# Will this change to a Trainium2 kernel pass its check?

The kernel runs 3 model parts in a row (internlm, longf, tinymoe) on the 8 cores of one Trainium2 chip. It is written with Tile and Bass and kept as a source tree under src/, which a build step joins into one file. The check builds it, runs it in the instruction-level simulator with the race detector on, and compares the outputs with a reference. The source before the change passes.

## The change

~~~diff
--- a/src/internlm/config.py
+++ b/src/internlm/config.py
@@ -13,12 +13,7 @@
 CHUNKS = 2
 ANGLE_PARTS = (range(1), range(1, TILES))
 READ = 768
-NEAR_COLUMNS = READ // 8
 FAR_COLUMNS = (WIDTH - READ) // 8
-BOTH = FAR_COLUMNS + NEAR_COLUMNS
-PACK = TILES * FAR_COLUMNS + NEAR_COLUMNS
 OWN = (TILES - 1) * ROWS
-BANK_OWNERS = 3
-def spot(i):
-    return slice(BOTH + (i - 1) * FAR_COLUMNS, BOTH + i * FAR_COLUMNS) if i else slice(0, BOTH)
+SPOT = 32
 
--- a/src/internlm/loads.py
+++ b/src/internlm/loads.py
@@ -1,7 +1,7 @@
 import concourse.bass as bass
 from src.common.stream import Load
 from src.common.types import P
-from src.internlm.config import ANGLE_PARTS, CHUNKS, READ, ROWS, STEPS, TILES, WEIGHTS
+from src.internlm.config import ANGLE_PARTS, CHUNKS, FAR_COLUMNS, QUERIES, READ, ROWS, STEPS, TILES, WEIGHTS
 def projection_loads(k, plan, c, weights):
     size = STEPS // CHUNKS
     for w in weights:
@@ -25,8 +25,13 @@
     yield from angle_loads(k, plan, 1)
     yield from x[3:]
 def output_loads(k, plan, core):
-    yield Load(plan.w_o, plan.w_o[:], k.ins["internlm_w_o"][:, :].rearrange("(g p) n -> p g n", p=P))
-    for i in range(1, TILES):
-        mine = plan.x_rows[(i - 1) * ROWS : i * ROWS, :]
+    w = k.ins["internlm_w_o"]
+    heads = w[bass.ds(core * (QUERIES * P), QUERIES * P), 0:READ].rearrange("(g p) n -> p g n", p=P)
+    yield Load(plan.w_near, plan.w_near[:], heads)
+    for i in range(TILES):
+        mine = plan.x_rows[i * ROWS : (i + 1) * ROWS, :]
         yield Load(plan.x_rows, mine, k.ins["internlm_x"][bass.ds(core * ROWS + i * P, ROWS), 0:READ])
+def far_loads(k, plan, core):
+    src = k.ins["internlm_w_o"][:, bass.ds(core * FAR_COLUMNS + READ, FAR_COLUMNS)].rearrange("(r g p) n -> p r g n", g=QUERIES, p=P)
+    yield Load(plan.w_far, plan.w_far[:], src, "gpsimd")
 
--- a/src/internlm/output.py
+++ b/src/internlm/output.py
@@ -1,64 +1,55 @@
 from src.common import rows
 from src.common.evac import copy
 from src.common.first import on_first
-from src.common.norms import add_parts
 from src.common.pe import chain
-from src.common.types import ALU, CORES, ENGINE, F32, P
-from src.internlm.config import BANK_OWNERS, BOTH, FAR_COLUMNS, NEAR_COLUMNS, OWN, QUERIES, READ, ROWS, TILES, spot
+from src.common.types import CORES, ENGINE, F32, P
+from src.internlm.config import FAR_COLUMNS, OWN, QUERIES, READ, ROWS, SPOT, TILES
 HALVES = rows.columns(0, READ, READ // 2)
-FAR, FIRST = slice(0, FAR_COLUMNS), slice(FAR_COLUMNS, BOTH)
-def share(k, banks, plan, i, columns):
-    bank = banks.take("share", [P, columns.stop - columns.start], F32)
-    chain(k.nc, bank[:], [(plan.mixed[i][:, g, :], plan.w_o[:, g, columns]) for g in range(QUERIES)])
-    return bank[:]
 def near_part(k, link, plan, i, engines=("act", "dve")):
     part = plan.near_part.take()
     for columns, engine in zip(HALVES, engines):
-        copy(k.nc, engine, part[:, columns], share(k, k.parts, plan, i, columns))
+        bank = k.parts.take("share", [P, READ // 2], F32)
+        chain(k.nc, bank[:], [(plan.mixed[i][:, g, :], plan.w_near[:, g, columns]) for g in range(QUERIES)])
+        copy(k.nc, engine, part[:, columns], bank[:])
     rows.scatter(link, plan.near_parts[i][:], part[:])
+def own_rows(plan, i):
+    return plan.y_rows[(i - 1) * SPOT : (i - 1) * SPOT + ROWS, :] if i else plan.y_first[:]
+def sum_rows(k, plan, i):
+    out, spot = own_rows(plan, i), slice((i - 1) * SPOT, (i - 1) * SPOT + ROWS) if i else slice(0, ROWS)
+    mine = k.consts.ident[: OWN + ROWS, i * ROWS : (i + 1) * ROWS]
+    for columns, engine in zip(HALVES, ("act", "dve")):
+        bank = k.flips.take("sums", [P, READ // 2], F32)[spot, :]
+        chain(k.nc, bank, [(mine, plan.x_rows[:, columns]), (k.consts.owners(), plan.near_parts[i][:, columns])])
+        copy(k.nc, engine, out[:, columns], bank)
 def near_sum(k, link, plan, i):
-    mine = k.consts.ident[:OWN, (i - 1) * ROWS : i * ROWS]
-    for columns, engine in zip(HALVES, ("act", "dve")):
-        bank = k.flips.take("sums", [ROWS, READ // 2], F32)
-        pairs = [(mine, plan.x_rows[:, columns]), (k.consts.owners(), plan.near_parts[i][:, columns])]
-        chain(k.nc, bank[:], pairs)
-        copy(k.nc, engine, plan.y_rows[i][:, columns], bank[:])
-    rows.gather(link, plan.y_near[i][:], plan.y_rows[i][:])
-def by_owners(columns, width, count):
-    for first in range(0, CORES, count):
-        owners = slice(first, min(first + count, CORES))
-        yield owners, slice(columns + owners.start * width, columns + owners.stop * width)
-def far_part(k, link, plan, i, engines=("act", "dve")):
-    part, n = plan.far_part.take(), 0
-    part = part[:] if i == 0 else part[:, :, FAR]
-    for width, first, count, mine in ((FAR_COLUMNS, READ, BANK_OWNERS, FAR), (NEAR_COLUMNS, 0, CORES // 2, FIRST))[: 2 if i == 0 else 1]:
-        for owners, columns in by_owners(first, width, count):
-            bank = share(k, k.parts if i == 1 else k.far, plan, i, columns)
-            copy(k.nc, engines[n % len(engines)], part[:, owners, mine], bank.rearrange("t (s c) -> t s c", c=width))
-            n += 1
-    link.scatter(plan.far_parts[i][:], part, "R t S c -> S t R c")
-def far_sum(k, plan, i):
-    out = plan.y_far[:, spot(i)]
-    add_parts(k.nc, out, plan.far_parts[i][:])
-    k.nc.vector.tensor_tensor(out, out, plan.x_far[:, spot(i)], ALU.add)
+    sum_rows(k, plan, i)
+    rows.gather(link, plan.y_near[i][:], own_rows(plan, i))
+def gather_heads(link, plan, i):
+    link.gather(plan.mix_all[i][:], plan.mixed[i][:], "R e g t -> S e R g t")
+def own_far(plan, i):
+    return plan.y_far[:, i * FAR_COLUMNS : (i + 1) * FAR_COLUMNS]
+def project_far(k, plan, i):
+    out = k.far.take("far", [P, FAR_COLUMNS], F32)
+    heads = [(plan.mix_all[i][:, r, g, :], plan.w_far[:, r, g, :]) for r in range(CORES) for g in range(QUERIES)]
+    chain(k.nc, out[:], [(k.consts.ident[:], own_far(plan, i)), *heads])
+    copy(k.nc, "act", own_far(plan, i), out[:])
 def send_far(link, plan):
-    plan.landed = link.to_first([plan.far[:, :, :]], [(lambda rank: plan.far[rank, :, :], plan.y_far[:])])
+    pairs = [(lambda rank: plan.far[rank, :, :], plan.y_far[:]), (lambda rank: plan.first[rank, :, :], plan.y_first[:])]
+    plan.landed = link.to_first([plan.far[:, :, :], plan.first[:, :, :]], pairs)
 def store_near(k, plan, tiles):
     def store():
         for i in tiles:
             k.nc.sync.dma_start(out=k.outs[0][i * P : (i + 1) * P, 0:READ], in_=plan.y_near[i][:])
     on_first(k.tc, store)
 def store_far(k, link, plan):
-    out, far = k.outs[0], plan.far[1:, :, :].rearrange("r p c -> p r c")
-    def others(rows, first, width):
-        return rows[:, first + width : first + CORES * width].rearrange("t (r c) -> t r c", c=width)
+    out, far, queue = k.outs[0], plan.far[1:, :, :].rearrange("r p c -> p r c"), k.nc.sync
     def store():
-        queue = k.nc.sync
+        own = plan.y_far[:].rearrange("p (i c) -> p i c", i=TILES)
+        queue.dma_start(out=out[:, READ : READ + FAR_COLUMNS].rearrange("(i p) c -> p i c", p=P), in_=own)
+        queue.dma_start(out=out[0:ROWS, 0:READ], in_=plan.y_first[:])
+        queue.dma_start(out=out[ROWS:P, 0:READ].rearrange("(r t) c -> r t c", t=ROWS), in_=plan.first[1:, :, :])
         for i in range(TILES):
-            tile = out[i * P : (i + 1) * P, :]
-            at = spot(i).start
-            for first, width, at in ((READ, FAR_COLUMNS, at), (0, NEAR_COLUMNS, at + FAR_COLUMNS))[: 1 if i else 2]:
-                queue.dma_start(out=tile[:, first : first + width], in_=plan.y_far[:, at : at + width])
-                queue.dma_start(out=others(tile, first, width), in_=far[:, :, at : at + width])
+            others = out[i * P : (i + 1) * P, READ + FAR_COLUMNS :].rearrange("t (r c) -> t r c", c=FAR_COLUMNS)
+            queue.dma_start(out=others, in_=far[:, :, i * FAR_COLUMNS : (i + 1) * FAR_COLUMNS])
     link.collect([plan.landed], store, ENGINE.SP)
 
--- a/src/internlm/plan.py
+++ b/src/internlm/plan.py
@@ -3,12 +3,10 @@
 from src.common.types import BF16, CORES, F32, P
 from src.internlm.config import (
     ANGLE_PARTS,
-    BOTH,
     CHUNKS,
     FAR_COLUMNS,
     HEAD,
     OWN,
-    PACK,
     QUERIES,
     READ,
     ROWS,
@@ -29,24 +27,26 @@
                 name, width = WEIGHTS[w]
                 self.w[c][w] = s.take(name, [P, STEPS // CHUNKS, width], BF16, "load-attn2")
         self.xT = Ring(a, "xT", [P, STEPS, P], BF16, A, 2, "attn1")
-        s = k.area(GATHERED, D + 36_864)
-        self.near_parts = {i: s.take("near_parts", [P, READ], BF16, "load-attn2") for i in tiles if i}
-        self.far_parts = [s.take("far_parts", [P, CORES, FAR_COLUMNS if i else BOTH], BF16, "load-crit2") for i in tiles]
-        self.w_o = s.take("w_o", [P, QUERIES, WIDTH], BF16, "load-crit2")
+        self.mix_all = [a.sbuf("mix_all", [P, CORES, QUERIES, P], BF16, GATHERED + 4096 * i, "load-crit2") for i in tiles]
+        s = k.area(D + 28_672, D + 36_864)
+        self.w_far = s.take("w_far", [P, CORES, QUERIES, FAR_COLUMNS], BF16, "load-crit2")
+        self.w_near = s.take("w_near", [P, QUERIES, READ], BF16, "load-crit2")
         s = k.area(Y_ALL, Y_ALL + 20_480)
         self.y_near = {i: s.take("y_near", [P, READ], BF16, "load-attn2") for i in tiles if i}
-        self.y_rows = {i: s.take("y_rows", [ROWS, READ], BF16, "attn1-ffn2") for i in tiles if i}
-        self.x_rows = s.take("x_rows", [OWN, READ], BF16, "load-attn2")
-        self.x_far = s.take("x_far", [P, PACK], BF16, "load-moe")
-        self.y_far = s.take("y_far", [P, PACK], BF16, "crit2-moe")
-        self.far = k.nc.dram_tensor("far", [CORES, P, PACK], BF16)
+        self.near_parts = {i: s.take("near_parts", [P, READ], BF16, "load-attn2") for i in tiles if i}
+        self.near_part = s.ring("near_part", [P, READ], BF16, 2, "attn1-attn2")
+        self.x_rows = s.take("x_rows", [OWN + ROWS, READ], BF16, "load-moe")
+        self.y_rows = s.take("y_rows", [P, READ], BF16, "attn1-ffn2")
+        self.y_far = s.take("y_far", [P, TILES * FAR_COLUMNS], BF16, "load-moe")
+        self.far = k.nc.dram_tensor("far", [CORES, P, TILES * FAR_COLUMNS], BF16)
+        self.first = k.nc.dram_tensor("first", [CORES, ROWS, READ], BF16)
+        self.near_parts[0] = a.sbuf("first_parts", [P, READ], BF16, GATHERED + 16_384, "moe")
+        self.y_first = a.sbuf("y_first", [ROWS, READ], BF16, GATHERED + 17_920, "moe")
         self.first_xT = a.sbuf("first_xT", [P, STEPS, P], BF16, A + 8192, "attn1-attn2")
-        self.near_part = s.ring("near_part", [P, READ], BF16, 2, "attn1-attn2")
         self.junk = Ring(a, "junk", [P, WIDTH], BF16, A + 24_576, 1, "load-attn1")
         self.xg = Ring(a, "xg", [P, WIDTH], BF16, A + 28_672, 2, "load-attn1")
         self.gain = a.sbuf("gain", [P, WIDTH], BF16, B + 25_600, "load-attn1")
         self.gain_row = a.sbuf("gain_row", [1, WIDTH], BF16, B + 29_696, "load")
-        self.far_part = Ring(a, "far_part", [P, CORES, BOTH], BF16, B + 25_600, 2, "proj1-attn2")
         s = k.area(WORK, WORK_END)
         self.angles = [
             [s.take(name, [P, len(part), HEAD // 2], BF16, "load-attn1") for name in ("cos", "sin")] for part in ANGLE_PARTS
--- a/src/internlm/tokens.py
+++ b/src/internlm/tokens.py
@@ -3,7 +3,7 @@
 from src.common.norms import inverse_root, mean_square
 from src.common.pe import flip
 from src.common.types import ALU, BF16, F32, P
-from src.internlm.config import EPS, FAR_COLUMNS, NEAR_COLUMNS, READ, STEPS, WIDTH, spot
+from src.internlm.config import EPS, FAR_COLUMNS, READ, STEPS, WIDTH
 HALF = STEPS // 2
 def spread_gain(k, plan):
     size = WIDTH // 4
@@ -25,10 +25,8 @@
     roots(k, plan, i, core)
 def roots(k, plan, i, core):
     inverse_root(k.nc, plan.root[:, i : i + 1], plan.mean_square[:, i : i + 1], EPS, k.consts.half[:])
-    mine = plan.x_far[:, spot(i)]
-    k.nc.gpsimd.tensor_copy(mine[:, :FAR_COLUMNS], plan.x[i][:, bass.ds(core * FAR_COLUMNS + READ, FAR_COLUMNS)])
-    if i == 0:
-        k.nc.gpsimd.tensor_copy(mine[:, FAR_COLUMNS:], plan.x[i][:, bass.ds(core * NEAR_COLUMNS, NEAR_COLUMNS)])
+    mine = plan.y_far[:, i * FAR_COLUMNS : (i + 1) * FAR_COLUMNS]
+    k.nc.gpsimd.tensor_copy(mine, plan.x[i][:, bass.ds(core * FAR_COLUMNS + READ, FAR_COLUMNS)])
 def flip_tokens(k, plan, i):
     xT = plan.flipped[i] = plan.xT.take() if i else plan.first_xT
     blocks = plan.scaled[i][:].rearrange("t (p s) -> t s p", s=STEPS)
--- a/src/longf/loads.py
+++ b/src/longf/loads.py
@@ -1,6 +1,7 @@
 import concourse.bass as bass
 from src.common.stream import Load
 from src.common.types import P
+from src.internlm.output import own_rows
 from src.longf.config import FIRST_TILE, HALF, HEAD, HEADS, NORMS, OWN, ROW_DOWN, ROW_NORMS, ROW_O, ROW_QKV, ROWS_A_TILE, TILES, WORKERS
 HEAD_COLUMNS = HEADS * HEAD
 def by_step(src):
@@ -27,6 +28,6 @@
     for j in range(TILES):
         for h in range(2):
             at = h * OWN + j * ROWS_A_TILE
-            rows = before.y_rows[FIRST_TILE + j][:, h * HALF : (h + 1) * HALF]
+            rows = own_rows(before, FIRST_TILE + j)[:, h * HALF : (h + 1) * HALF]
             k.nc.sync.dma_start(out=plan.x_own[at : at + ROWS_A_TILE, :], in_=rows)
 
--- a/src/longf/plan.py
+++ b/src/longf/plan.py
@@ -60,11 +60,10 @@
         self.y = s.take("y2", [P, HALF], BF16, "ffn2-out")
         s = k.area(WEIGHTS2 + 4608, WEIGHTS2 + 13_824)
         self.part = [s.take("part2", [P, CORES, STEPS // 2, OWN], BF16, "moe") for _ in range(2)]
-        s = k.area(GATHERED, GATHERED + 6144)
+        s = k.area(GATHERED + 4096, GATHERED + 16_384)
         self.midT_all = s.take("mid2T_all", [P, CORES, STEPS, OWN], BF16, "ffn2")
-        s = k.area(D + 34_816, D + 36_864)
+        self.parts = [s.take("parts2", [P, CORES, STEPS // 2 * OWN], BF16, "ffn2") for _ in range(2)]
+        s = k.area(GATHERED + 19_456, GATHERED + 20_480)
         self.x_own = s.take("x2_own", [P, HALF], BF16, "ffn2")
         self.eighth = s.take("b_down_eighth", [P, STEPS], F32, "ffn2")
-        s = k.area(D + 28_672, D + 36_864)
-        self.parts = [s.take("parts2", [P, CORES, STEPS // 2 * OWN], BF16, "ffn2") for _ in range(2)]
 
--- a/src/main.py
+++ b/src/main.py
@@ -5,7 +5,7 @@
     columns = ("internlm_w_q", "internlm_w_k", "internlm_w_v", "longf_w_up", "tinymoe_gates")
     experts = ("tinymoe_w_gate", "tinymoe_w_up", "tinymoe_w_down")
     spec = {name: (None, EIGHT) for name in columns} | {name: (EIGHT, None, None) for name in experts}
-    return spec | {"internlm_w_o": (EIGHT, None), "longf_b_up": (EIGHT,), "longf_w_down": (EIGHT, None)}
+    return spec | {"longf_b_up": (EIGHT,), "longf_w_down": (EIGHT, None)}
 def tile_stack_internlm_longf_tinymoe_kernel(tc, ins, outs):
     with ExitStack() as stack:
         run(tc, ins, outs, stack)
--- a/src/schedule.py
+++ b/src/schedule.py
@@ -9,6 +9,7 @@
 from src.internlm import output as output1
 from src.internlm import qkv as qkv1
 from src.internlm import tokens as tokens1
+from src.internlm.config import TILES as TILES1
 from src.internlm.plan import Plan as Plan1
 from src.longf import attention as attention2
 from src.longf import loads as loads2
@@ -23,7 +24,7 @@
 from src.tinymoe import tokens as tokens3
 from src.tinymoe.pipeline import Pipeline
 from src.tinymoe.plan import Plan as Plan3
-LATER_SENDS = 8
+LATER_SENDS = 9
 class Schedule:
     def __init__(self, k):
         self.k = k
@@ -44,7 +45,8 @@
         self.load(loads1.first_loads(self.k, self.one))
         self.core, self.pool_core = self.k.nc.sync.partition_id(), self.k.nc.gpsimd.partition_id()
         one, two = self.one, self.two
-        arrivals = (*one.near_parts.values(), *one.y_near.values(), *one.far_parts, two.near_mix_all, two.near_parts, two.near_out_rows)
+        near = [t for i in range(1, TILES1) for t in (one.near_parts[i], one.y_near[i])]
+        arrivals = (*near, *one.mix_all, two.near_mix_all, two.near_parts, two.near_out_rows)
         self.connect([t[:] for t in arrivals], len(arrivals), spare=LATER_SENDS)
     def internlm(self):
         k, p = self.k, self.one
@@ -58,6 +60,7 @@
             qkv1.project(k, p, i, c, (0,), (i, c) == (0, 0), c == 1)
         return {
             "load_w_o": lambda: self.load(loads1.output_loads(k, p, self.core)),
+            "load_far": lambda: self.load(loads1.far_loads(k, p, self.pool_core)),
             "stats": lambda i: tokens1.statistics(k, p, i, self.pool_core),
             "square": lambda i, half: tokens1.square_half(k, p, i, half),
             "add_squares": lambda i: tokens1.add_squares(k, p, i, self.pool_core),
@@ -83,8 +86,9 @@
             "mix": lambda i: attention1.mix_values(k, p, i),
             "near_part": lambda i, *engines: output1.near_part(k, self.link, p, i, engines or ("act", "dve")),
             "near_sum": lambda i: output1.near_sum(k, self.link, p, i),
-            "far_part": lambda i, *engines: output1.far_part(k, self.link, p, i, engines or ("act", "dve")),
-            "far_sum": lambda i: output1.far_sum(k, p, i),
+            "heads": lambda i: output1.gather_heads(self.link, p, i),
+            "far_out": lambda i: output1.project_far(k, p, i),
+            "first_sum": lambda: output1.sum_rows(k, p, 0),
             "send_far": lambda: output1.send_far(self.link, p),
             "store_near": lambda *tiles: output1.store_near(k, p, tiles),
             "store_far": lambda: output1.store_far(k, self.link, p),
@@ -92,9 +96,10 @@
     def longf(self):
         k, p = self.k, self.two
         def own_links():
-            self.connect([t[:] for t in (p.mix_all, p.midT_all, *p.parts)], 4, "own")
+            self.connect([t[:] for t in (p.mix_all, p.midT_all, *p.parts, self.one.near_parts[0])], 5, "own")
         def last_links():
-            self.connect([p.midT_all[:], self.three.parts[:], self.three.y_all[:], self.one.far[:, :, :]], 4, "last")
+            arrivals = (p.midT_all[:], self.three.parts[:], self.three.y_all[:], self.one.far[:, :, :], self.one.first[:, :, :])
+            self.connect(arrivals, 4, "last")
         group = attention2.near_group()
         tile = attention2.tile_group
         near_steps = (
--- a/src/score.py
+++ b/src/score.py
@@ -31,8 +31,10 @@
 mix = step("mix")
 near_part = step("near_part")
 near_sum = step("near_sum")
-far_part = step("far_part")
-far_sum = step("far_sum")
+heads = step("heads")
+far_out = step("far_out")
+first_sum = step("first_sum")
+load_far = step("load_far")
 send_far = step("send_far")
 store_near = step("store_near")
 store_far = step("store_far")
@@ -75,34 +77,36 @@
 load_lower = step("load_lower")
 INTERNLM = (
     spread_gain(), wake(20), scale(0), flip(0), stats(0), load_w_o(), load_biases(), load_rows(), load_lift(1, 0),
-    kv(0, 0), scale(1), flip(1), stats(1), kv(0, 1), raise_key(), turn_key(), scale(2), load_heads(),
+    kv(0, 0), scale(1), flip(1), stats(1), kv(0, 1), raise_key(), turn_key(), scale(2), load_heads(), load_far(),
     kv(1, 0), kv(1, 1), flip_key(), flip(2), stats(2), q(1, 0), q(1, 1), scale(3), raise_heads(1), turn(1), kv(2, 0),
     flip(3), stats(3), kv(2, 1), flip_heads(1), q(2, 0), score(1), begin_weights(1), q(2, 1), raise_heads(2), end_weights(1), turn(2),
     kv(3, 0), late_consts(), kv(3, 1), flip_weights(1), scale(4), q(3, 0), flip_heads(2), mix(1), q(3, 1), raise_heads(3),
-    score(2), begin_weights(2), turn(3), near_part(1, "act", "act"), square(4, 0), flip(4), flip_heads(3), end_weights(2), score(3), near_consts(),
-    flip_weights(2, "act", "act"), begin_weights(3), kv(4, 0), mix(2), kv(4, 1), end_weights(3), flip_weights(3), near_part(2), square(4, 1), add_squares(4), mix(3), q(4, 0),
-    near_part(3), q(4, 1), raise_heads(4), turn(4),
+    score(2), begin_weights(2), turn(3), near_part(1, "act", "act"), square(4, 0), flip(4), flip_heads(3), end_weights(2), score(3),
+    near_consts(), flip_weights(2, "act", "act"), begin_weights(3), kv(4, 0), mix(2), kv(4, 1), end_weights(3), flip_weights(3), near_part(2),
+    square(4, 1), add_squares(4), mix(3), q(4, 0), near_part(3), q(4, 1), raise_heads(4), turn(4),
 )
 CROSSING = (
-    near_sum(1), wake(8), near_sum(2), wake(8), near_sum(3), mark_sent(1), load_lift(1, 1, after=1), load_lift(0, 1),
+    near_sum(1), q(0, 0), near_sum(2), q(0, 1), raise_query(), near_sum(3), heads(1), heads(2), mark_sent(1), load_lift(1, 1, after=1),
+    load_lift(0, 1),
     flip_heads(4), score(4), flip2(0), begin_weights(4), project2(0), flip2(1), flip_heads2(0), project2(1), flip_heads2(1), flip2(2),
     project2(2), flip_heads2(2),
 )
 LONGF = (
-    near_attend(0), near_attend(1), end_weights(4), near(0), flip_weights(4), near_attend(2), mix(4), near_attend(3), mark_sent(2),
+    near_attend(0), near_attend(1), near(0), wake(10), near_attend(2), near_attend(3), heads(3), mark_sent(2),
     load_lift(0, 0, after=2), load_lower(0), load_small(),
-    near_part(4), q(0, 0), q(0, 1), flip_rows(), raise_query(), turn_query(), weigh2(0),
-    near(1), flip_query(), near(2), far_part(1, "act"), near(3), near(4), wake(4), near(5), near(6), near_sum(4),
-    weigh2(1), score(0), wake(8),
-    near(7), mark_sent(3), load_lift(2, 1, after=3), load_lift(2, 0), begin_weights(0), far_part(2), end_weights(0), flip2(3), project2(3),
-    flip_weights(0), flip_heads2(3), mix(0), far_part(3), widen_gain(),
+    end_weights(4), flip_weights(4), flip_rows(), mix(4), wake(8),
+    near(1), near_part(4, "act", "act"), far_out(1), near(2), near(3), near(4), wake(4), near(5), near(6), heads(4),
+    near_sum(4), turn_query(), flip_query(), weigh2(0), wake(8),
+    near(7), mark_sent(3), load_lift(2, 1, after=3), load_lift(2, 0), far_out(2), flip2(3), project2(3), weigh2(1), flip_heads2(3),
+    score(0), far_out(3), widen_gain(),
 )
 TINYMOE = (
-    flip3(), flip_weights2(0), mix2(0), weigh2(2), flip_weights2(1), lift(0, 0), mix2(1), lift(0, 1), far_part(4), far_part(0), load_own(), links(0),
-    flip_weights2(2), weigh2(3), mix2(2), lift(0, 2), lift(0, 3), flip_weights2(3), mix2(3), own(0), load_lower(1), load_lift(3),
-    load_lower(2), lift(1, 0), scales(), far_sum(1), lift(1, 1), lift(1, 2), factors(), gate(0), lift(1, 3), gate(1), far_sum(2),
-    spread_norm(0), spread_norm(1), lower(0), far_sum(3), lift(2, 0), lift(2, 1), own(1), lift(2, 2), lift(2, 3), own(2), mark_sent(6),
-    load_lift(4, after=6), load_lower(3), load_lower(4), far_sum(4), gate(2), lower(1), far_sum(0), expert(3), own_lift(0), own_lift(1), own_lift(2),
+    flip3(), flip_weights2(0), mix2(0), begin_weights(0), weigh2(2), flip_weights2(1), lift(0, 0), mix2(1), end_weights(0), lift(0, 1),
+    flip_weights2(2), weigh2(3), mix2(2), lift(0, 2), flip_weights(0), lift(0, 3), flip_weights2(3), mix(0), heads(0), mix2(3), far_out(4),
+    load_own(), links(0), own(0), load_lower(1), load_lift(3),
+    load_lower(2), lift(1, 0), scales(), near_part(0), lift(1, 1), far_out(0), lift(1, 2), factors(), gate(0), lift(1, 3), gate(1),
+    spread_norm(0), spread_norm(1), first_sum(), lower(0), lift(2, 0), lift(2, 1), own(1), lift(2, 2), lift(2, 3), own(2), mark_sent(6),
+    load_lift(4, after=6), load_lower(3), load_lower(4), gate(2), lower(1), expert(3), own_lift(0), own_lift(1), own_lift(2),
     own_lower(0), own_lower(1), own_lower(2), own(3), own_lower(3), own_lower(4), own_lower(5), own(4), links(1), send_far(),
     store_near(1, 2, 3, 4), expert(4), own(5), store_far(), lower(4), finish(0), own(6), own(7), finish(1), finish(2),
 )
--- a/src/tinymoe/plan.py
+++ b/src/tinymoe/plan.py
@@ -19,9 +19,9 @@
             self.up.append(a.sbuf("up", [P, STEPS, HIDDEN], BF16, lift + MATRIX, lift_life))
             self.down.append(a.sbuf("down", [P, HIDDEN_STEPS, WIDTH], BF16, lower, lower_life))
         s = k.area(WORK + 2048, WORK_END - 3296)
+        self.hT = s.take("hT", [P, STEPS, TOKENS], BF16, "moe-moe2")
         self.gated = s.ring("gated", [P, HIDDEN_STEPS, TOKENS], F32, 2, "moe-moe2")
         self.lifted = s.ring("lifted", [P, HIDDEN_STEPS, TOKENS], F32, 2, "moe-moe2")
-        self.hT = s.take("hT", [P, STEPS, TOKENS], BF16, "moe-moe2")
         self.root = s.take("root3", [P, TOKENS], F32, "moe-moe2")
         self.factor = s.take("factor", [P, EXPERTS, TOKENS], F32, "moe-moe2")
         source = SOURCE_WIDTH // P
@@ -37,7 +37,7 @@
         self.gain_raw = s.take("gain3", [P, STEPS // 2, 2], BF16, "attn2-moe2")
         self.gain = s.take("gain3_wide", [P, STEPS // 2, 2], F32, "attn2-moe2")
         self.gates = s.take("gates", [TOKENS, EXPERTS], BF16, "attn2-moe2")
-        s = k.area(GATHERED + 6144, GATHERED + 20_480)
+        s = k.area(D + 28_672, D + 36_864)
         self.parts = s.take("parts3", [TOKENS, CORES, COLUMNS], BF16, "ffn2-out")
         self.y_all = s.take("y3_all", [TOKENS, CORES, COLUMNS], BF16, "ffn2-out")
         self.total = s.take("total3", [TOKENS, COLUMNS], BF16, "ffn2-out")
~~~

## Review

The diff raises LATER_SENDS to 9, adds near_parts[0] to the "own" links and first to the "last" links. The question of this look: where are connect, LATER_SENDS, spare, to_first and collect defined and called in src?

~~~text
$ grep -rnE 'LATER_SENDS|connect\(|spare|to_first|def collect|def gather|def scatter|owners\(|\.ring\(|def mark_sent|own_links|last_links' src
src/tinymoe/output.py:8:def scatter(link, plan):
src/tinymoe/output.py:12:    plan.landed = link.to_first([plan.y_all[:]], [(lambda rank: plan.y_all[:, rank, :], plan.total[:])])
src/tinymoe/plan.py:22:        self.gated = s.ring("gated", [P, HIDDEN_STEPS, TOKENS], F32, 2, "moe-moe2")
src/tinymoe/plan.py:23:        self.lifted = s.ring("lifted", [P, HIDDEN_STEPS, TOKENS], F32, 2, "moe-moe2")
src/tinymoe/plan.py:35:        self.hidden = k.area(D, D + 1536).ring("hidden3", [P, HIDDEN_STEPS, TOKENS], BF16, 2, "moe-moe2")
src/schedule.py:26:LATER_SENDS = 8
src/schedule.py:34:    def connect(self, outs, sends, stream=None, spare=0):
src/schedule.py:36:        self.link = self.links.enter_context(exchange(self.k.tc, outs, sends, stream, spare))
src/schedule.py:48:        self.connect([t[:] for t in arrivals], len(arrivals), spare=LATER_SENDS)
src/schedule.py:94:        def own_links():
src/schedule.py:95:            self.connect([t[:] for t in (p.mix_all, p.midT_all, *p.parts)], 4, "own")
src/schedule.py:96:        def last_links():
src/schedule.py:97:            self.connect([p.midT_all[:], self.three.parts[:], self.three.y_all[:], self.one.far[:, :, :]], 4, "last")
src/schedule.py:139:            "links": lambda n: (own_links, last_links)[n](),
src/internlm/output.py:23:        pairs = [(mine, plan.x_rows[:, columns]), (k.consts.owners(), plan.near_parts[i][:, columns])]
src/internlm/output.py:27:def by_owners(columns, width, count):
src/internlm/output.py:35:        for owners, columns in by_owners(first, width, count):
src/internlm/output.py:45:    plan.landed = link.to_first([plan.far[:, :, :]], [(lambda rank: plan.far[rank, :, :], plan.y_far[:])])
src/internlm/plan.py:44:        self.near_part = s.ring("near_part", [P, READ], BF16, 2, "attn1-attn2")
src/internlm/plan.py:57:        self.raw = s.ring("raw", [P, TURNED, HEAD], BF16, 1, "attn1")
src/internlm/plan.py:58:        self.qk = s.ring("qk", [P, TURNED, HEAD], BF16, 1, "attn1")
src/internlm/plan.py:59:        self.part = s.ring("part", [P, 2, TURNED, HEAD], BF16, 1, "attn1")
src/internlm/plan.py:62:        self.weights = s.ring("weights", [P, TILES, P], BF16, 2, "attn1")
src/internlm/plan.py:63:        self.weightsT = s.ring("weightsT", [P, TILES, QUERIES, P], BF16, 1, "attn1")
src/internlm/plan.py:64:        self.small = s.ring("small", [P, 4, QUERIES], F32, 4, "attn1")
src/internlm/plan.py:65:        self.mix = k.area(X_OWN, Y_ALL).ring("mix", [P, QUERIES, P], BF16, TILES, "attn1-attn2")
src/common/first.py:25:def collect(tc, handle, received, store, *queues):
src/common/rows.py:2:def scatter(link, landing, part):
src/common/rows.py:4:def gather(link, out, mine):
src/common/consts.py:29:        self.spread_owners(self.owned[:, PAD : PAD + ROWS])
src/common/consts.py:32:    def spread_owners(self, out):
src/common/consts.py:36:    def owners(self, tile=0, tiles=1):
src/common/exchange.py:5:    def __init__(self, tc, handle, spare):
src/common/exchange.py:6:        self.tc, self.handle, self.used = tc, handle, spare
src/common/exchange.py:12:    def to_first(self, wholes, pairs):
src/common/exchange.py:16:    def collect(self, received, store, *queues):
src/common/exchange.py:18:    def gather(self, out, src, pattern, **sizes):
src/common/exchange.py:20:    def scatter(self, out, src, pattern, **sizes):
src/common/exchange.py:23:def exchange(tc, outs, sends, stream=None, spare=0):
src/common/exchange.py:24:    with tc.collective(replica_groups=CHIP, shared_outs=outs, sems=sends + spare, stream=stream) as handle:
(53 lines in all)
~~~

The last result put connect at schedule.py:34-36 and last_links at 96-97 with 4 sends. This look asks what connect and load do, and in which order LATER_SENDS and the link streams are used.

~~~text
$ cat -n src/schedule.py | sed -n '26,105p'
26	LATER_SENDS = 8
27	class Schedule:
28	    def __init__(self, k):
29	        self.k = k
30	        self.one, self.two, self.three = Plan1(k), Plan2(k), Plan3(k)
31	        self.links = ExitStack()
32	        self.link = self.mark = None
33	        self.steps = self.internlm() | self.longf() | self.tinymoe()
34	    def connect(self, outs, sends, stream=None, spare=0):
35	        self.links.close()
36	        self.link = self.links.enter_context(exchange(self.k.tc, outs, sends, stream, spare))
37	    def play(self, steps):
38	        for step in steps:
39	            self.mark = step.after
40	            self.steps[step.name](*step.numbers)
41	    def load(self, loads):
42	        self.k.stream.load(loads, self.mark)
43	    def begin(self):
44	        self.load(loads1.first_loads(self.k, self.one))
45	        self.core, self.pool_core = self.k.nc.sync.partition_id(), self.k.nc.gpsimd.partition_id()
46	        one, two = self.one, self.two
47	        arrivals = (*one.near_parts.values(), *one.y_near.values(), *one.far_parts, two.near_mix_all, two.near_parts, two.near_out_rows)
48	        self.connect([t[:] for t in arrivals], len(arrivals), spare=LATER_SENDS)
49	    def internlm(self):
50	        k, p = self.k, self.one
51	        def kv(i, c):
52	            if c == 0:
53	                qkv1.open_bank(k, p, i)
54	            qkv1.project(k, p, i, c, (1, 2), c == 0, (i, c) == (0, 1))
55	        def q(i, c):
56	            if (i, c) == (0, 0):
57	                qkv1.open_bank(k, p, i)
58	            qkv1.project(k, p, i, c, (0,), (i, c) == (0, 0), c == 1)
59	        return {
60	            "load_w_o": lambda: self.load(loads1.output_loads(k, p, self.core)),
61	            "stats": lambda i: tokens1.statistics(k, p, i, self.pool_core),
62	            "square": lambda i, half: tokens1.square_half(k, p, i, half),
63	            "add_squares": lambda i: tokens1.add_squares(k, p, i, self.pool_core),
64	            "flip": lambda i: tokens1.flip_tokens(k, p, i),
65	            "spread_gain": lambda: tokens1.spread_gain(k, p),
66	            "scale": lambda i: tokens1.scale_tokens(k, p, i),
67	            "kv": kv,
68	            "q": q,
69	            "raise_heads": lambda i: qkv1.scale_heads(k, p, i),
70	            "raise_key": lambda: qkv1.scale_heads(k, p, 0, qkv1.KEY),
71	            "raise_query": lambda: qkv1.scale_heads(k, p, 0, qkv1.QUERY),
72	            "turn": lambda i: qkv1.turn_heads(k, p, i),
73	            "turn_key": lambda: qkv1.turn_heads(k, p, 0, qkv1.KEY),
74	            "turn_query": lambda: qkv1.turn_heads(k, p, 0, qkv1.QUERY),
75	            "flip_key": lambda: qkv1.flip_heads(k, p, 0, qkv1.KEY),
76	            "flip_query": lambda: qkv1.flip_heads(k, p, 0, qkv1.QUERY),
77	            "flip_heads": lambda i: qkv1.flip_heads(k, p, i),
78	            "weigh": lambda i: attention1.weigh(k, p, i),
79	            "begin_weights": lambda i: attention1.begin_weights(k, p, i),
80	            "end_weights": lambda i: attention1.end_weights(k, p, i),
81	            "flip_weights": lambda i, *engines: attention1.flip_weights(k, p, i, engines or ("dve", "act")),
82	            "score": lambda i: attention1.score_heads(k, p, i),
83	            "mix": lambda i: attention1.mix_values(k, p, i),
84	            "near_part": lambda i, *engines: output1.near_part(k, self.link, p, i, engines or ("act", "dve")),
85	            "near_sum": lambda i: output1.near_sum(k, self.link, p, i),
86	            "far_part": lambda i, *engines: output1.far_part(k, self.link, p, i, engines or ("act", "dve")),
87	            "far_sum": lambda i: output1.far_sum(k, p, i),
88	            "send_far": lambda: output1.send_far(self.link, p),
89	            "store_near": lambda *tiles: output1.store_near(k, p, tiles),
90	            "store_far": lambda: output1.store_far(k, self.link, p),
91	        }
92	    def longf(self):
93	        k, p = self.k, self.two
94	        def own_links():
95	            self.connect([t[:] for t in (p.mix_all, p.midT_all, *p.parts)], 4, "own")
96	        def last_links():
97	            self.connect([p.midT_all[:], self.three.parts[:], self.three.y_all[:], self.one.far[:, :, :]], 4, "last")
98	        group = attention2.near_group()
99	        tile = attention2.tile_group
100	        near_steps = (
101	            lambda: near.begin_projection(k, p, self.one),
102	            lambda: near.end_projection(k, p),
103	            lambda: near.norm_mid(k, p),
104	            lambda: near.flip_mid(k, p),
105	            lambda: near.lift(k, p),
~~~

The printed lines show connect passing outs, sends, stream and spare to exchange (36), with the previous links closed first; mark_sent was not in range. From the definition at exchange.py:23: how are semaphores indexed per send, and what does to_first take per pair?

~~~text
$ cat -n src/common/exchange.py | sed -n '1,60p'
1	from contextlib import contextmanager
2	from src.common import first
3	from src.common.types import CHIP
4	class Exchange:
5	    def __init__(self, tc, handle, spare):
6	        self.tc, self.handle, self.used = tc, handle, spare
7	    def _send(self, out, src, **pattern):
8	        sem = self.handle.sems[self.used]
9	        self.used += 1
10	        got = self.handle.remote_dma_broadcast_einops(out, src, remote_sem=sem, **pattern)
11	        self.handle.wait_inc(sem, got, acquire=[out])
12	    def to_first(self, wholes, pairs):
13	        sem = self.handle.sems[self.used]
14	        self.used += 1
15	        return sem, first.send(self.tc, self.handle, sem, pairs), wholes
16	    def collect(self, received, store, *queues):
17	        first.collect(self.tc, self.handle, received, store, *queues)
18	    def gather(self, out, src, pattern, **sizes):
19	        self._send(out, src, repeat=pattern, sizes=sizes)
20	    def scatter(self, out, src, pattern, **sizes):
21	        self._send(out, src, rearrange=pattern, sizes=sizes)
22	@contextmanager
23	def exchange(tc, outs, sends, stream=None, spare=0):
24	    with tc.collective(replica_groups=CHIP, shared_outs=outs, sems=sends + spare, stream=stream) as handle:
25	        yield Exchange(tc, handle, spare)
~~~

One semaphore serves each gather, scatter or whole to_first (exchange.py:7-15), starting at index spare. send_far now gives two pairs to one semaphore. The grep placed collect at first.py:25: how do send and collect count the increments, acquire both wholes, and gate the store?

~~~text
$ cat -n src/common/first.py | sed -n '1,60p'
1	from concourse.replica_groups import PhysicalAddress, get_dma_mask_from_physical, logical_to_physical_core_id
2	from src.common.types import CORES, ENGINE
3	NODE = 128
4	def arms(tc, *engines):
5	    for arm in tc.SwitchCoreId(list(engines), n=NODE):
6	        yield arm.logical % CORES, arm
7	def route(arm):
8	    phys = int(logical_to_physical_core_id(arm.logical - arm.logical % CORES, arm.node_id_4))
9	    return PhysicalAddress.from_phys(phys, node_id=arm.node_id_4), get_dma_mask_from_physical(arm.pa.phys, phys)
10	def send(tc, handle, sem, pairs):
11	    gains = 0
12	    for rank, arm in arms(tc, ENGINE.Pool):
13	        if rank == 0:
14	            handle.wait_entry_barrier(synchronizes=[landing(0) for landing, _ in pairs])
15	            continue
16	        first, mask = route(arm)
17	        for landing, src in pairs:
18	            handle.remote_dma(landing(rank), src, remote_sem=sem, pid=first.pnc, routing_id=first.rid, dma_engine_mask=mask)
19	        gains += mask.bit_count() * len(pairs) if arm.logical < CORES else 0
20	    return gains
21	def on_first(tc, store):
22	    for rank, _ in arms(tc, ENGINE.SP):
23	        if rank == 0:
24	            store()
25	def collect(tc, handle, received, store, *queues):
26	    for rank, _ in arms(tc, ENGINE.Pool, *queues):
27	        if rank == 0:
28	            for sem, gain, landings in received:
29	                handle.wait_inc(sem, gain, acquire=landings)
30	            store()
~~~

first.py:13-20 lists one entry-barrier landing per pair and multiplies gains by len(pairs); 26-30 acquires all landings before store. The diff gives the new tiles first_parts and y_first the life "moe" and runs begin_weights(0) among TINYMOE steps. Where are lives, area, GATHERED, WORK and Y_ALL defined?

~~~text
$ grep -rnE '^(A|B|C|D|X_OWN|Y_ALL|GATHERED|WORK|WORK_END|WEIGHTS2|LIVES|PHASES|ORDER)\b|load-crit2|crit2-moe|attn1-attn2|"attn1"|def area|def sbuf|moe-moe2|"moe"|"ffn2"|TINYMOE|GATHERED|D \+|Y_ALL' src
src/tinymoe/plan.py:2:from src.common.memory import GATHERED, WORK, WORK_END
src/tinymoe/plan.py:7:    (A, "crit2-moe", A + 2 * MATRIX, "attn2-moe"),
src/tinymoe/plan.py:8:    (B, "load-moe", B + 2 * MATRIX, "crit2-moe"),
src/tinymoe/plan.py:9:    (C + MATRIX, "ffn2-moe", C, "moe"),
src/tinymoe/plan.py:22:        self.gated = s.ring("gated", [P, HIDDEN_STEPS, TOKENS], F32, 2, "moe-moe2")
src/tinymoe/plan.py:23:        self.lifted = s.ring("lifted", [P, HIDDEN_STEPS, TOKENS], F32, 2, "moe-moe2")
src/tinymoe/plan.py:24:        self.hT = s.take("hT", [P, STEPS, TOKENS], BF16, "moe-moe2")
src/tinymoe/plan.py:25:        self.root = s.take("root3", [P, TOKENS], F32, "moe-moe2")
src/tinymoe/plan.py:26:        self.factor = s.take("factor", [P, EXPERTS, TOKENS], F32, "moe-moe2")
src/tinymoe/plan.py:28:        d = k.area(D + 3520, GATHERED)
src/tinymoe/plan.py:29:        self.scale = d.take("scale3", [TOKENS, 1], F32, "moe")
src/tinymoe/plan.py:30:        self.high = d.take("high", [TOKENS, 1], BF16, "moe")
src/tinymoe/plan.py:31:        self.low = d.take("low", [TOKENS, 1], F32, "moe")
src/tinymoe/plan.py:32:        self.scales = d.take("scales", [TOKENS, 2, TOKENS], BF16, "moe")
src/tinymoe/plan.py:33:        self.yT = d.take("yT", [P, source, TOKENS], BF16, "moe-moe2")
src/tinymoe/plan.py:34:        self.squares = d.take("squares", [P, source, TOKENS], BF16, "moe")
src/tinymoe/plan.py:35:        self.hidden = k.area(D, D + 1536).ring("hidden3", [P, HIDDEN_STEPS, TOKENS], BF16, 2, "moe-moe2")
src/tinymoe/plan.py:40:        s = k.area(GATHERED + 6144, GATHERED + 20_480)
src/score.py:100:TINYMOE = (
src/schedule.py:196:        for steps in (score.INTERNLM, score.CROSSING, score.LONGF, score.TINYMOE):
src/internlm/plan.py:2:from src.common.memory import GATHERED, WORK, WORK_END, X_OWN, Y_ALL
src/internlm/plan.py:31:        self.xT = Ring(a, "xT", [P, STEPS, P], BF16, A, 2, "attn1")
src/internlm/plan.py:32:        s = k.area(GATHERED, D + 36_864)
src/internlm/plan.py:34:        self.far_parts = [s.take("far_parts", [P, CORES, FAR_COLUMNS if i else BOTH], BF16, "load-crit2") for i in tiles]
src/internlm/plan.py:35:        self.w_o = s.take("w_o", [P, QUERIES, WIDTH], BF16, "load-crit2")
src/internlm/plan.py:36:        s = k.area(Y_ALL, Y_ALL + 20_480)
src/internlm/plan.py:41:        self.y_far = s.take("y_far", [P, PACK], BF16, "crit2-moe")
src/internlm/plan.py:43:        self.first_xT = a.sbuf("first_xT", [P, STEPS, P], BF16, A + 8192, "attn1-attn2")
src/internlm/plan.py:44:        self.near_part = s.ring("near_part", [P, READ], BF16, 2, "attn1-attn2")
src/internlm/plan.py:57:        self.raw = s.ring("raw", [P, TURNED, HEAD], BF16, 1, "attn1")
src/internlm/plan.py:58:        self.qk = s.ring("qk", [P, TURNED, HEAD], BF16, 1, "attn1")
src/internlm/plan.py:59:        self.part = s.ring("part", [P, 2, TURNED, HEAD], BF16, 1, "attn1")
src/internlm/plan.py:60:        self.qkT = s.take("qkT", [P, TILES, TURNED, P], BF16, "attn1")
src/internlm/plan.py:61:        self.v = s.take("v", [P, TILES, HEAD], BF16, "attn1")
src/internlm/plan.py:62:        self.weights = s.ring("weights", [P, TILES, P], BF16, 2, "attn1")
src/internlm/plan.py:63:        self.weightsT = s.ring("weightsT", [P, TILES, QUERIES, P], BF16, 1, "attn1")
src/internlm/plan.py:64:        self.small = s.ring("small", [P, 4, QUERIES], F32, 4, "attn1")
src/internlm/plan.py:65:        self.mix = k.area(X_OWN, Y_ALL).ring("mix", [P, QUERIES, P], BF16, TILES, "attn1-attn2")
src/common/arena.py:4:A, B, C, D = (n * SLOT for n in range(4))
src/common/arena.py:8:PHASES = ("load", "attn1", "proj1", "attn2", "crit2", "ffn2", "moe", "moe2", "out")
(69 lines in all)
~~~

arena.py:8 gives nine phases; weights, weightsT, small, qkT and v carry "attn1" (internlm/plan.py:60-64), while gated, lifted and hT are "moe-moe2". GATHERED was imported, its value not shown. With begin_weights(0) after flip3, where in WORK do these internlm tiles lie?

~~~text
$ cat -n src/internlm/plan.py | sed -n '14,72p'
14	    ROWS,
15	    STEPS,
16	    TILES,
17	    TURNED,
18	    WEIGHTS,
19	    WIDTH,
20	)
21	class Plan:
22	    def __init__(self, k):
23	        a = k.arena
24	        tiles = range(TILES)
25	        self.x = [a.sbuf("x", [P, WIDTH], BF16, C + 4096 * i, "load-attn2" if i == TILES - 1 else "load-attn1") for i in tiles]
26	        s, self.w = k.area(C + 20_480, C + 36_864), [[None] * len(WEIGHTS) for _ in range(CHUNKS)]
27	        for w in (1, 2, 0):
28	            for c in range(CHUNKS):
29	                name, width = WEIGHTS[w]
30	                self.w[c][w] = s.take(name, [P, STEPS // CHUNKS, width], BF16, "load-attn2")
31	        self.xT = Ring(a, "xT", [P, STEPS, P], BF16, A, 2, "attn1")
32	        s = k.area(GATHERED, D + 36_864)
33	        self.near_parts = {i: s.take("near_parts", [P, READ], BF16, "load-attn2") for i in tiles if i}
34	        self.far_parts = [s.take("far_parts", [P, CORES, FAR_COLUMNS if i else BOTH], BF16, "load-crit2") for i in tiles]
35	        self.w_o = s.take("w_o", [P, QUERIES, WIDTH], BF16, "load-crit2")
36	        s = k.area(Y_ALL, Y_ALL + 20_480)
37	        self.y_near = {i: s.take("y_near", [P, READ], BF16, "load-attn2") for i in tiles if i}
38	        self.y_rows = {i: s.take("y_rows", [ROWS, READ], BF16, "attn1-ffn2") for i in tiles if i}
39	        self.x_rows = s.take("x_rows", [OWN, READ], BF16, "load-attn2")
40	        self.x_far = s.take("x_far", [P, PACK], BF16, "load-moe")
41	        self.y_far = s.take("y_far", [P, PACK], BF16, "crit2-moe")
42	        self.far = k.nc.dram_tensor("far", [CORES, P, PACK], BF16)
43	        self.first_xT = a.sbuf("first_xT", [P, STEPS, P], BF16, A + 8192, "attn1-attn2")
44	        self.near_part = s.ring("near_part", [P, READ], BF16, 2, "attn1-attn2")
45	        self.junk = Ring(a, "junk", [P, WIDTH], BF16, A + 24_576, 1, "load-attn1")
46	        self.xg = Ring(a, "xg", [P, WIDTH], BF16, A + 28_672, 2, "load-attn1")
47	        self.gain = a.sbuf("gain", [P, WIDTH], BF16, B + 25_600, "load-attn1")
48	        self.gain_row = a.sbuf("gain_row", [1, WIDTH], BF16, B + 29_696, "load")
49	        self.far_part = Ring(a, "far_part", [P, CORES, BOTH], BF16, B + 25_600, 2, "proj1-attn2")
50	        s = k.area(WORK, WORK_END)
51	        self.angles = [
52	            [s.take(name, [P, len(part), HEAD // 2], BF16, "load-attn1") for name in ("cos", "sin")] for part in ANGLE_PARTS
53	        ]
54	        self.root = s.take("root", [P, TILES], F32, "load-attn1")
55	        self.mean_square = s.take("mean_square", [P, TILES], F32, "load-attn1")
56	        self.squares = s.take("squares", [P, 2], F32, "load-attn1")
57	        self.raw = s.ring("raw", [P, TURNED, HEAD], BF16, 1, "attn1")
58	        self.qk = s.ring("qk", [P, TURNED, HEAD], BF16, 1, "attn1")
59	        self.part = s.ring("part", [P, 2, TURNED, HEAD], BF16, 1, "attn1")
60	        self.qkT = s.take("qkT", [P, TILES, TURNED, P], BF16, "attn1")
61	        self.v = s.take("v", [P, TILES, HEAD], BF16, "attn1")
62	        self.weights = s.ring("weights", [P, TILES, P], BF16, 2, "attn1")
63	        self.weightsT = s.ring("weightsT", [P, TILES, QUERIES, P], BF16, 1, "attn1")
64	        self.small = s.ring("small", [P, 4, QUERIES], F32, 4, "attn1")
65	        self.mix = k.area(X_OWN, Y_ALL).ring("mix", [P, QUERIES, P], BF16, TILES, "attn1-attn2")
66	        self.scaled, self.flipped, self.projected, self.raws, self.heads = {}, {}, {}, {}, {}
67	        self.scores, self.scored, self.weighted, self.mixed = {}, {}, {}, {}
68	    def angles_of(self, i):
69	        part = next(n for n, tiles in enumerate(ANGLE_PARTS) if i in tiles)
70	        return [t[:, i - ANGLE_PARTS[part][0], :] for t in self.angles[part]]
~~~

arena.py:8 gives the phases, and the grep placed gated, lifted and hT at lines 22-24 of the tinymoe plan; the diff shows their area starting at WORK + 2048. The diff moves hT to the front there; which bytes do hT, gated, lifted, root3 and factor cover, in declaration order?

~~~text
$ cat -n src/tinymoe/plan.py | sed -n '1,50p'
1	from src.common.arena import A, B, C, D
2	from src.common.memory import GATHERED, WORK, WORK_END
3	from src.common.types import BF16, CORES, F32, P
4	from src.tinymoe.config import COLUMNS, EXPERTS, HIDDEN, HIDDEN_STEPS, SOURCE_WIDTH, STEPS, TOKENS, WIDTH
5	MATRIX = 12_288
6	PLACES = (
7	    (A, "crit2-moe", A + 2 * MATRIX, "attn2-moe"),
8	    (B, "load-moe", B + 2 * MATRIX, "crit2-moe"),
9	    (C + MATRIX, "ffn2-moe", C, "moe"),
10	    (A, "moe2", A + 2 * MATRIX, "moe2"),
11	    (B, "moe2", B + 2 * MATRIX, "moe2"),
12	)
13	class Plan:
14	    def __init__(self, k):
15	        a = k.arena
16	        self.gate, self.up, self.down = [], [], []
17	        for lift, lift_life, lower, lower_life in PLACES:
18	            self.gate.append(a.sbuf("gate", [P, STEPS, HIDDEN], BF16, lift, lift_life))
19	            self.up.append(a.sbuf("up", [P, STEPS, HIDDEN], BF16, lift + MATRIX, lift_life))
20	            self.down.append(a.sbuf("down", [P, HIDDEN_STEPS, WIDTH], BF16, lower, lower_life))
21	        s = k.area(WORK + 2048, WORK_END - 3296)
22	        self.gated = s.ring("gated", [P, HIDDEN_STEPS, TOKENS], F32, 2, "moe-moe2")
23	        self.lifted = s.ring("lifted", [P, HIDDEN_STEPS, TOKENS], F32, 2, "moe-moe2")
24	        self.hT = s.take("hT", [P, STEPS, TOKENS], BF16, "moe-moe2")
25	        self.root = s.take("root3", [P, TOKENS], F32, "moe-moe2")
26	        self.factor = s.take("factor", [P, EXPERTS, TOKENS], F32, "moe-moe2")
27	        source = SOURCE_WIDTH // P
28	        d = k.area(D + 3520, GATHERED)
29	        self.scale = d.take("scale3", [TOKENS, 1], F32, "moe")
30	        self.high = d.take("high", [TOKENS, 1], BF16, "moe")
31	        self.low = d.take("low", [TOKENS, 1], F32, "moe")
32	        self.scales = d.take("scales", [TOKENS, 2, TOKENS], BF16, "moe")
33	        self.yT = d.take("yT", [P, source, TOKENS], BF16, "moe-moe2")
34	        self.squares = d.take("squares", [P, source, TOKENS], BF16, "moe")
35	        self.hidden = k.area(D, D + 1536).ring("hidden3", [P, HIDDEN_STEPS, TOKENS], BF16, 2, "moe-moe2")
36	        s = k.area(WORK_END - 128, WORK_END)
37	        self.gain_raw = s.take("gain3", [P, STEPS // 2, 2], BF16, "attn2-moe2")
38	        self.gain = s.take("gain3_wide", [P, STEPS // 2, 2], F32, "attn2-moe2")
39	        self.gates = s.take("gates", [TOKENS, EXPERTS], BF16, "attn2-moe2")
40	        s = k.area(GATHERED + 6144, GATHERED + 20_480)
41	        self.parts = s.take("parts3", [TOKENS, CORES, COLUMNS], BF16, "ffn2-out")
42	        self.y_all = s.take("y3_all", [TOKENS, CORES, COLUMNS], BF16, "ffn2-out")
43	        self.total = s.take("total3", [TOKENS, COLUMNS], BF16, "ffn2-out")
44	        self.part = a.sbuf("part3", [TOKENS, WIDTH], BF16, C, "moe2-out")
~~~

internlm/plan.py:57-64 keeps v, weights, weightsT and small in WORK; tinymoe/plan.py:21-26 lays gated, lifted, hT, root3 and factor from WORK+2048. The diff runs lift(0, 0) to lift(0, 3) between begin_weights(0) and mix(0). Which steps write gated and lifted?

~~~text
$ cat -n src/tinymoe/experts.py | sed -n '1,60p'
1	from src.common.pe import chain
2	from src.common.types import ALU, F32, FN, P
3	from src.tinymoe.config import BANK_COLUMNS, EXPERTS, HIDDEN_STEPS, SOURCE_WIDTH, STEPS, TOKENS, WIDTH
4	def lift_banks(k, count=2):
5	    return [k.lifts.take("lift", [P, HIDDEN_STEPS, TOKENS], F32) for _ in range(count)]
6	def lift_matrix(k, plan, w, bank, steps):
7	    for f in steps:
8	        last = chain(k.nc, bank[:, f, :], [(w[:, s, f * P : (f + 1) * P], plan.hT[:, s, :]) for s in range(STEPS)])
9	    return last
10	def lift(k, plan, x, quarter, sums):
11	    which, half = divmod(quarter, 2)
12	    if half == 0:
13	        sums += lift_banks(k, 1)
14	    lift_matrix(k, plan, (plan.gate, plan.up)[which][x], sums[which], (2 * half, 2 * half + 1))
15	def gate(k, plan, x, sums):
16	    nc = k.nc
17	    gated, lifted, hidden = plan.gated.take(), plan.lifted.take(), plan.hidden.take()
18	    wide = [P, HIDDEN_STEPS, TOKENS]
19	    nc.vector.tensor_tensor(gated[:], sums[0][:], plan.root[:].unsqueeze(1).to_broadcast(wide), ALU.mult)
20	    nc.scalar.activation(gated[:], gated[:], FN.Silu)
21	    nc.vector.tensor_tensor(lifted[:], sums[1][:], plan.factor[:, x, :].unsqueeze(1).to_broadcast(wide), ALU.mult)
22	    nc.vector.tensor_tensor(hidden[:], gated[:], lifted[:], ALU.mult)
23	    return hidden
24	def lower(k, plan, x, hidden, sums):
25	    if x == EXPERTS - 1:
26	        for c, bank in enumerate(sums):
27	            residual(k, plan, c, bank)
28	    for c, bank in enumerate(sums):
29	        for f in range(HIDDEN_STEPS):
30	            columns = plan.down[x][:, f, c * BANK_COLUMNS : (c + 1) * BANK_COLUMNS]
31	            first, last = (x, f) == (0, 0), (x, f) == (EXPERTS - 1, HIDDEN_STEPS - 1)
32	            end = k.nc.tensor.matmul(bank[:], lhsT=hidden[:, f, :], rhs=columns, start=first, stop=last, skip_group_check=True)
33	    return end
34	def residual(k, plan, c, bank):
35	    for at in range(0, BANK_COLUMNS, 2 * P):
36	        s = (c * BANK_COLUMNS + at) // (2 * P) % (SOURCE_WIDTH // (2 * P))
37	        for b in range(2):
38	            out = bank[:, at + b : at + 2 * P : 2]
39	            k.nc.tensor.matmul(out, lhsT=plan.yT[:, 2 * s + b, :], rhs=k.consts.eighth[:], start=False, stop=False, skip_group_check=True)
40	def output_banks(k):
41	    return [k.arena.psum("down3", [TOKENS, BANK_COLUMNS], F32, bank) for bank in (1, 6, 7)][: WIDTH // BANK_COLUMNS]
~~~

experts.py:4-23 shows lift writes PSUM banks of k.lifts and gate takes gated and lifted, after mix(0). Banks now weigh: score(0) precedes flip3 and mix2(0), begin_weights(0) follows. Which banks back k.far, k.parts, k.flips and k.lifts, and which steps take them?

~~~text
$ grep -rnE 'Ring\([^)]*|psum\(|k\.[a-z_]+\.take\(|banks\.take\(|\.psum|X_OWN *=|Y_ALL *=|GATHERED *=|WORK *=|WORK_END *=|WEIGHTS2 *=|X_OWN, |TOKENS *=|HEAD *=|QUERIES *=|TURNED *=' src
src/tinymoe/tokens.py:10:        bank, mine = k.flips.take("flip", [P, SOURCE_STEPS // 2, TOKENS], BF16), range(b, SOURCE_STEPS, 2)
src/tinymoe/tokens.py:21:    total = k.sums.take("squares", [TOKENS, 1], F32)
src/tinymoe/tokens.py:32:    root = k.sums.take("root", [P, TOKENS], F32)
src/tinymoe/tokens.py:35:    factor = k.sums.take("factor", [P, EXPERTS, TOKENS], F32)
src/tinymoe/experts.py:5:    return [k.lifts.take("lift", [P, HIDDEN_STEPS, TOKENS], F32) for _ in range(count)]
src/tinymoe/experts.py:41:    return [k.arena.psum("down3", [TOKENS, BANK_COLUMNS], F32, bank) for bank in (1, 6, 7)][: WIDTH // BANK_COLUMNS]
src/tinymoe/config.py:1:TOKENS = 96
src/schedule.py:131:            "wake": lambda n: keep_warm(k.nc, k.flips.take("warm", [P, P], F32)[:], k.consts.ident[:], n),
src/schedule.py:132:            "warm": lambda n, bank=0: keep_warm(k.nc, k.arena.psum("warm", [P, 512], F32, bank)[:], p.w_o[:, 0, 0:512], 2 * n),
src/internlm/tokens.py:11:        columns, bank = slice(n * size, (n + 1) * size), k.spread.take("gain", [P, size], F32)
src/internlm/tokens.py:36:        bank = k.flips.take("flip", [P, HALF, P], BF16)
src/internlm/config.py:2:TOKENS = 640
src/internlm/config.py:7:HEAD = 128
src/internlm/config.py:8:QUERIES = 2
src/internlm/config.py:10:TURNED = QUERIES + 1
src/internlm/output.py:11:    bank = banks.take("share", [P, columns.stop - columns.start], F32)
src/internlm/output.py:22:        bank = k.flips.take("sums", [ROWS, READ // 2], F32)
src/internlm/plan.py:2:from src.common.memory import GATHERED, WORK, WORK_END, X_OWN, Y_ALL
src/internlm/plan.py:31:        self.xT = Ring(a, "xT", [P, STEPS, P], BF16, A, 2, "attn1")
src/internlm/plan.py:45:        self.junk = Ring(a, "junk", [P, WIDTH], BF16, A + 24_576, 1, "load-attn1")
src/internlm/plan.py:46:        self.xg = Ring(a, "xg", [P, WIDTH], BF16, A + 28_672, 2, "load-attn1")
src/internlm/plan.py:49:        self.far_part = Ring(a, "far_part", [P, CORES, BOTH], BF16, B + 25_600, 2, "proj1-attn2")
src/internlm/plan.py:65:        self.mix = k.area(X_OWN, Y_ALL).ring("mix", [P, QUERIES, P], BF16, TILES, "attn1-attn2")
src/internlm/qkv.py:11:    plan.projected[i] = k.heads.take("qkv", [P, QKV], F32)
src/internlm/qkv.py:42:    bank = k.flips.take("flip", [P, len(heads), P], BF16)
src/common/arena.py:14:        self.banks = stack.enter_context(tc.psum_pool(name="banks", bufs=1))
src/common/arena.py:33:    def psum(self, name, shape, dtype, bank):
src/common/arena.py:48:        return Ring(self.arena, name, shape, dtype, self._room(name, shape, dtype, count), count, life)
src/common/arena.py:55:        return self.arena.psum(name, shape, dtype, bank)
src/common/memory.py:3:WEIGHTS2 = CONSTANTS_END
src/common/memory.py:4:X_OWN = WEIGHTS2 + 23_040
src/common/memory.py:5:Y_ALL = X_OWN + 2560
src/common/memory.py:7:WORK = BIASES + 1792
src/common/memory.py:8:WORK_END = END
src/common/memory.py:11:GATHERED = D + 8192
src/longf/params.py:8:    bank = k.flips.take("flip", [P, BLOCKS, 8], BF16)
src/longf/tokens.py:9:    bank = k.flips.take("flip", [P, STEPS, P], BF16)
src/longf/config.py:1:TOKENS = 512
src/longf/config.py:4:HEAD = 64
src/longf/near.py:21:    return [k.near.take(name, [count, HALF], F32) for _ in range(2)]
(55 lines in all)
~~~

The result listed takes, with 39 of its 55 lines printed, not the bank numbers; arena.psum takes a bank argument (arena.py:33), and the values of WEIGHTS2 and of mix's area, X_OWN to Y_ALL, appeared in memory.py:3-5. Where are flips, far, parts and lifts defined, which areas overlap WORK and X_OWN, and who calls lift_banks?

~~~text
$ grep -rnE '\b(flips|lifts|far|parts|sums|heads|near|spread|scores|mixes)\b[^=(]* = .*([Bb]ank|[Rr]ing)|k\.area\((WORK|X_OWN|WEIGHTS2|Y_ALL|BIASES)|lift_banks\(|k\.(scores?|mixes|values|weighs?|tall|near|mixed)\.take|output_banks\(' src
src/tinymoe/experts.py:4:def lift_banks(k, count=2):
src/tinymoe/experts.py:13:        sums += lift_banks(k, 1)
src/tinymoe/experts.py:40:def output_banks(k):
src/tinymoe/plan.py:21:        s = k.area(WORK + 2048, WORK_END - 3296)
src/tinymoe/plan.py:36:        s = k.area(WORK_END - 128, WORK_END)
src/tinymoe/pipeline.py:12:        banks, gated, lifted, hidden = lift_banks(k), plan.gated.take(), plan.lifted.take(), plan.hidden.take()
src/schedule.py:166:                self.sums = experts3.output_banks(k)
src/internlm/plan.py:36:        s = k.area(Y_ALL, Y_ALL + 20_480)
src/internlm/plan.py:50:        s = k.area(WORK, WORK_END)
src/internlm/plan.py:65:        self.mix = k.area(X_OWN, Y_ALL).ring("mix", [P, QUERIES, P], BF16, TILES, "attn1-attn2")
src/common/program.py:13:        self.flips = Banks(self.arena, [0, 1])
src/common/program.py:14:        self.spread = Banks(self.arena, [2, 3, 4, 5])
src/common/program.py:18:        self.mixes = Banks(self.arena, [5])
src/common/program.py:19:        self.heads = Banks(self.arena, [7, 6])
src/common/program.py:20:        self.parts = Banks(self.arena, [4, 5])
src/common/program.py:21:        self.far = Banks(self.arena, [6, 7])
src/common/program.py:22:        self.near = Banks(self.arena, [2, 3])
src/common/program.py:23:        self.scores = Banks(self.arena, [4, 5, 0, 1, 0, 1, 0, 1, 0, 1])
src/common/program.py:24:        self.sums = Banks(self.arena, [6, 7])
src/common/program.py:25:        self.lifts = Banks(self.arena, [2, 3, 4, 5])
src/longf/near.py:21:    return [k.near.take(name, [count, HALF], F32) for _ in range(2)]
src/longf/plan.py:8:        s = k.area(WEIGHTS2, X_OWN)
src/longf/plan.py:13:        s = k.area(BIASES, WORK)
src/longf/plan.py:27:        s = k.area(WORK, WORK_END - 1760)
src/longf/plan.py:51:        s = k.area(WORK_END - 1760, WORK_END - 128)
src/longf/plan.py:54:        s = k.area(X_OWN, Y_ALL)
src/longf/plan.py:57:        s = k.area(WEIGHTS2, WEIGHTS2 + 4608)
src/longf/plan.py:61:        s = k.area(WEIGHTS2 + 4608, WEIGHTS2 + 13_824)
src/longf/own.py:40:    sums, bias = bank[:].rearrange("p (r t) -> p r t", t=OWN), plan.eighth[:, s : s + 1]
src/longf/attention.py:23:    out = k.scores.take("score2", [group.count, width], F32)
~~~

program.py:20-25 gives parts banks 4 and 5 and lifts banks 2, 3, 4 and 5, in one pool (arena.py:14). In the diff near_part(0) stands between lift(1, 0) and lift(1, 1). How does Banks.take rotate, and what does arena.psum do with the earlier tile of a bank?

~~~text
$ cat -n src/common/arena.py | sed -n '1,80p'
1	from math import prod
2	from src.common.types import BYTES
3	SLOT = 36_864
4	A, B, C, D = (n * SLOT for n in range(4))
5	SMALL = 4 * SLOT
6	END = 212_800
7	BANK = 2048
8	PHASES = ("load", "attn1", "proj1", "attn2", "crit2", "ffn2", "moe", "moe2", "out")
9	def size_of(shape, dtype):
10	    return -(-prod(shape[1:]) * BYTES[dtype] // 32) * 32
11	class Arena:
12	    def __init__(self, tc, stack):
13	        self.pool = stack.enter_context(tc.sbuf_pool(name="arena", bufs=1))
14	        self.banks = stack.enter_context(tc.psum_pool(name="banks", bufs=1))
15	        self.spots = []
16	        self.count = 0
17	    def fresh(self, name):
18	        self.count += 1
19	        return f"{name}_{self.count}"
20	    def claim(self, name, at, size, life):
21	        first, last = (PHASES.index(x) for x in (life.split("-") * 2)[:2])
22	        assert at % 32 == 0 and at + size <= END, (name, at, size)
23	        for other, lo, hi, since, until in self.spots:
24	            clash = at < hi and lo < at + size and first <= until and since <= last
25	            assert not clash, f"{name} and {other} share bytes"
26	        self.spots.append((name, at, at + size, first, last))
27	    def put(self, name, shape, dtype, at):
28	        label = self.fresh(name)
29	        return self.pool.tile(list(shape), dtype, name=label, tag=label, offset=at)
30	    def sbuf(self, name, shape, dtype, at, life):
31	        self.claim(name, at, size_of(shape, dtype), life)
32	        return self.put(name, shape, dtype, at)
33	    def psum(self, name, shape, dtype, bank):
34	        assert bank + -(-prod(shape[1:]) * BYTES[dtype] // BANK) <= 8, name
35	        label = self.fresh(name)
36	        return self.banks.tile(list(shape), dtype, name=label, tag=label, offset=bank * BANK)
37	class Area:
38	    def __init__(self, arena, start, end):
39	        self.arena, self.at, self.end = arena, start, end
40	    def _room(self, name, shape, dtype, count=1):
41	        at = self.at
42	        self.at += size_of(shape, dtype) * count
43	        assert self.at <= self.end, f"{name} ends at {self.at}, past {self.end}"
44	        return at
45	    def take(self, name, shape, dtype, life):
46	        return self.arena.sbuf(name, shape, dtype, self._room(name, shape, dtype), life)
47	    def ring(self, name, shape, dtype, count, life):
48	        return Ring(self.arena, name, shape, dtype, self._room(name, shape, dtype, count), count, life)
49	class Banks:
50	    def __init__(self, arena, banks, width=1):
51	        self.arena, self.places, self.turn = arena, banks[::width], 0
52	    def take(self, name, shape, dtype):
53	        bank = self.places[self.turn % len(self.places)]
54	        self.turn += 1
55	        return self.arena.psum(name, shape, dtype, bank)
56	class Ring:
57	    def __init__(self, arena, name, shape, dtype, at, count, life):
58	        self.arena, self.name, self.shape, self.dtype, self.at, self.count, self.turn = arena, name, list(shape), dtype, at, count, 0
59	        self.size = size_of(shape, dtype)
60	        arena.claim(name, at, self.size * count, life)
61	    def take(self):
62	        at = self.at + self.size * (self.turn % self.count)
63	        self.turn += 1
64	        return self.arena.put(self.name, self.shape, self.dtype, at)
~~~

arena.py:33-36 places each take under a fresh tag at bank times 2048, and takes rotate (53-54): lift(1, 0) is the third lifts take, likely bank 4, and near_part(0) likely opens on bank 4. How does Tile treat an overlapped tile that is used again later?

~~~text
$ grep -rnE '([Oo]verlap|[Rr]eleas|offset).*(tile|slot|pool)|(tile|slot|pool).*([Oo]verlap|releas)|[Dd]eadlock|use.after' docs
(library or docs, not printed)
~~~

The docs grep pointed to 02-tile.md:48, 206 and 246: line 48 holds back the first write to a tile placed with offset= until those written before it on the same bytes are used for the last time, line 246 makes a tile's release depend on all its accessors, and line 206, on a written order per engine, has the compile stop when nothing but an instruction further down the same engine's order would free a needed pool slot. Those lines did not show whether this kernel uses a written order. Is the bank 4 cycle what the check meets?

## Verdict

1. The change moves begin_weights(0), end_weights(0), flip_weights(0) and mix(0) from LONGF into TINYMOE and puts near_part(0) between lift(1, 0) and lift(1, 1), before gate(1).
2. Before, the diff's removed lines ran far_part(0) after lift(0, 1), on k.far, banks 6 and 7 (program.py:21), which lifts does not use.
3. lifts rotates through 2, 3, 4, 5 (program.py:25, arena.py:52-55). experts.py:12-13 takes a bank on quarters 0 and 2, so lift(1, 0) likely holds the third, bank 4; its step in schedule.py was not read.
4. near_part takes parts twice, 4 then 5 (program.py:20). Tiles 1 to 4 use eight takes and score(0) two, so near_part(0) likely starts on bank 4.
5. Its matmul would then wait for lift(1, 0)'s tile, whose users include lift(1, 1) on the tensor engine and gate(1). Both stand later in the score. For an engine that keeps the written order, 02-tile.md:206 names a deadlock at the compile when nothing but a later instruction of that engine would free the slot; likely the written order is kept here. This risk weighs most.
6. gated and lifted are taken by gate (experts.py:17), after mix(0): closed for v.
7. first_parts shares bytes with mix_all[4]; links(0) follows far_out(4) and shares near_parts[0], but the library's barrier was not read: open, likely ordered.
8. to_first counts both pairs (first.py:17-19). The nine spare semaphores likely cover five and four; stream handling was not read. X_OWN users (longf/plan.py:54) remain open.

Forecast: deadlock.

## The check

~~~text
tile_stack_internlm_longf_tinymoe.py: 40 modules, 1577 lines
E   concourse.bass_interp.DeadlockException: Deadlock detected!
E   Tile share_342_1931 (needed by I-1932, InstMatmult from src/common/pe.py:6) is waiting for a slot of tag 'share_342' (without tag= or offset=, a tile's tag is its name) of pool 'banks' (bufs=1); live tiles on the bytes of that tag's free slots: lift_339_1891.
E   Tile gate_99_209 (needed by I-3890, InstRemoteWaitInc from src/common/stream.py:19) is waiting for a slot of tag 'gate_99' (without tag= or offset=, a tile's tag is its name) of pool 'arena' (bufs=1); live tiles on the bytes of that tag's free slots: gate_90_200.
E   If tiles on the same bytes must be live at the same time, give one of them other bytes, for example with offset= or a larger ring window.
Core 0 deadlocked waiting for tile slot share_342_1931 (space=PSUM, bytes=262144, tag=Some("share_342_banks_100")) in I-1932
Core 0 deadlocked waiting for tile slot gate_99_209 (space=SB, bytes=1572864, tag=Some("gate_99_arena_97")) in I-3890
(cores stuck: [0]; every core's waits and its program are in check.log)
1 failed
~~~

## Finding the cause

The check met the bank 4 cycle: share_342 needs bytes that lift_339 still holds. A second wait, gate_99 on gate_90, is named as well. How does the schedule keep the lift sums per expert, and which steps does own(n) run after links(0)?

~~~text
$ cat -n src/schedule.py | sed -n '96,175p'
96	    def longf(self):
97	        k, p = self.k, self.two
98	        def own_links():
99	            self.connect([t[:] for t in (p.mix_all, p.midT_all, *p.parts, self.one.near_parts[0])], 5, "own")
100	        def last_links():
101	            arrivals = (p.midT_all[:], self.three.parts[:], self.three.y_all[:], self.one.far[:, :, :], self.one.first[:, :, :])
102	            self.connect(arrivals, 4, "last")
103	        group = attention2.near_group()
104	        tile = attention2.tile_group
105	        near_steps = (
106	            lambda: near.begin_projection(k, p, self.one),
107	            lambda: near.end_projection(k, p),
108	            lambda: near.norm_mid(k, p),
109	            lambda: near.flip_mid(k, p),
110	            lambda: near.lift(k, p),
111	            lambda: near.begin_lower(k, p),
112	            lambda: near.lower(k, self.link, p),
113	            lambda: near.sum_parts(k, self.link, p),
114	        )
115	        near_attention = (
116	            lambda: attention2.score_heads(k, p, group),
117	            lambda: attention2.soften(k, p, group),
118	            lambda: attention2.flip_weights(k, p, group),
119	            lambda: (attention2.mix_values(k, p, group, p.near_mix[:]), attention2.gather_near(self.link, p)),
120	        )
121	        own_steps = (
122	            lambda: attention2.scatter_own(self.link, p),
123	            lambda: own.project(k, p),
124	            lambda: own.gather_mid(k, self.link, p),
125	            lambda: own.scatter_parts(self.link, p, 0),
126	            lambda: own.scatter_parts(self.link, p, 1),
127	            lambda: own.add(k, p),
128	            lambda: own.finish(k, p),
129	            lambda: own.send(self.link, p),
130	        )
131	        return {
132	            "mark": lambda n: k.marks.pass_by(k.nc.tensor, n),
133	            "mark_sent": lambda n: k.marks.pass_by(k.nc.gpsimd, n),
134	            "hold_sends": lambda n: k.marks.hold_sends(n),
135	            "late_consts": lambda: k.consts.late(),
136	            "wake": lambda n: keep_warm(k.nc, k.flips.take("warm", [P, P], F32)[:], k.consts.ident[:], n),
137	            "warm": lambda n, bank=0: keep_warm(k.nc, k.arena.psum("warm", [P, 512], F32, bank)[:], p.w_o[:, 0, 0:512], 2 * n),
138	            "near_consts": lambda: near.constants(k, p),
139	            "flip_rows": lambda: params2.flip_rows(k, p),
140	            "spread_norm": lambda n: own.spread_norm(k, p, n),
141	            "flip2": lambda j: tokens2.flip_tokens(k, p, self.one, j),
142	            "project2": lambda j: qkv2.project(k, p, j),
143	            "flip_heads2": lambda j: qkv2.flip_heads(k, p, j),
144	            "links": lambda n: (own_links, last_links)[n](),
145	            "load_heads": lambda: self.load(loads2.head_loads(k, p, self.pool_core)),
146	            "load_biases": lambda: self.load(loads2.bias_loads(k, p, self.core)),
147	            "load_rows": lambda: self.load(loads2.row_loads(k, p)),
148	            "load_own": lambda: loads2.load_own_rows(k, p, self.one),
149	            "weigh2": lambda j: attention2.weigh(k, p, tile(j)),
150	            "flip_weights2": lambda j: attention2.flip_weights(k, p, tile(j)),
151	            "mix2": lambda j: attention2.mix_values(k, p, tile(j), attention2.owned(p, j)),
152	            "near_attend": lambda n: near_attention[n](),
153	            "near": lambda n: near_steps[n](),
154	            "own": lambda n: own_steps[n](),
155	            "own_lift": lambda f: own.lift(k, p, f),
156	            "own_lower": lambda s: own.lower(k, p, s),
157	        }
158	    def tinymoe(self):
159	        k, p = self.k, self.three
160	        sums, hidden = {}, {}
161	        def lift(x, *quarters):
162	            for quarter in quarters or range(4):
163	                experts3.lift(k, p, x, quarter, sums.setdefault(x, []))
164	        def gate(x):
165	            hidden[x] = experts3.gate(k, p, x, sums[x])
166	        pipeline = Pipeline(k.tc)
167	        def step(x):
168	            hidden[x] = pipeline.step(k, p, x, hidden[x - 1], self.sums)
169	        def lower(x):
170	            if x == 0:
171	                self.sums = experts3.output_banks(k)
172	            experts3.lower(k, p, x, hidden[x], self.sums)
173	        last_steps = (
174	            lambda: (output3.partial(k, p, self.sums), output3.scatter(self.link, p)),
175	            lambda: output3.finish(k, self.link, p),
~~~

schedule.py:160-163 appends lift banks per expert in sums; own(0) runs scatter_own. The second wait, gate_99 on gate_90, is unexplained. What does check.log print about these tiles and the engines' heads?

~~~text
$ grep -rnE 'gate_90|gate_99|lift_339|share_342|waiting|I-3890|blocked|needs' check.log
2:Core 0, ins I-1933, InstMatmult from src/common/pe.py:6 deadlocked waiting for instruction I-1932, InstMatmult from src/common/pe.py:6 to start in instruction I-1933
3:Core 0, ins I-1934, InstTensorCopy from src/common/evac.py:4 deadlocked waiting for instruction I-1933, InstMatmult from src/common/pe.py:6 to complete in instruction I-1934
4:Core 0, ins I-1936, InstMatmult from src/common/pe.py:6 deadlocked waiting for instruction I-1933, InstMatmult from src/common/pe.py:6 to start in instruction I-1936
5:Core 0, ins I-1937, InstMatmult from src/common/pe.py:6 deadlocked waiting for instruction I-1936, InstMatmult from src/common/pe.py:6 to start in instruction I-1937
6:Core 0, ins I-1938, InstTensorCopy from src/common/evac.py:6 deadlocked waiting for instruction I-1937, InstMatmult from src/common/pe.py:6 to complete in instruction I-1938
7:Core 0, ins I-1939, InstRemoteDMABroadcastHostgenTriggerAnt from src/common/exchange.py:10 deadlocked waiting for instruction I-1938, InstTensorCopy from src/common/evac.py:6 to complete in instruction I-1939
8:Core 0, ins I-1939, InstRemoteDMABroadcastHostgenTriggerAnt from src/common/exchange.py:10 deadlocked waiting for instruction I-1934, InstTensorCopy from src/common/evac.py:4 to complete in instruction I-1939
9:Core 0, ins I-1940, InstRemoteWaitInc from src/common/exchange.py:11 deadlocked waiting for instruction I-1939, InstRemoteDMABroadcastHostgenTriggerAnt from src/common/exchange.py:10 to complete in instruction I-1940
10:Core 0, ins I-1941, InstMatmult from src/common/pe.py:6 deadlocked waiting for instruction I-1937, InstMatmult from src/common/pe.py:6 to start in instruction I-1941
11:Core 0, ins I-1942, InstMatmult from src/common/pe.py:6 deadlocked waiting for instruction I-1941, InstMatmult from src/common/pe.py:6 to start in instruction I-1942
12:Core 0, ins I-1943, InstMatmult from src/common/pe.py:6 deadlocked waiting for instruction I-1942, InstMatmult from src/common/pe.py:6 to start in instruction I-1943
13:Core 0, ins I-1944, InstMatmult from src/common/pe.py:6 deadlocked waiting for instruction I-1943, InstMatmult from src/common/pe.py:6 to start in instruction I-1944
14:Core 0, ins I-1945, InstMatmult from src/common/pe.py:6 deadlocked waiting for instruction I-1944, InstMatmult from src/common/pe.py:6 to start in instruction I-1945
15:Core 0, ins I-1946, InstMatmult from src/common/pe.py:6 deadlocked waiting for instruction I-1945, InstMatmult from src/common/pe.py:6 to start in instruction I-1946
16:Core 0, ins I-1947, InstMatmult from src/common/pe.py:6 deadlocked waiting for instruction I-1946, InstMatmult from src/common/pe.py:6 to start in instruction I-1947
17:Core 0, ins I-1948, InstMatmult from src/common/pe.py:6 deadlocked waiting for instruction I-1947, InstMatmult from src/common/pe.py:6 to start in instruction I-1948
[cut]
~~~

The printed message says I-3890 is an InstRemoteWaitInc from stream.py:19 and needs gate_99. Is that wait a second cycle, or does it follow from the bank 4 cycle? This look asks what the stream waits for before a load takes its tile.

~~~text
$ cat -n src/common/stream.py | sed -n '1,70p'
1	from dataclasses import dataclass
2	from itertools import cycle, groupby
3	from typing import Any
4	@dataclass(frozen=True)
5	class Load:
6	    tile: Any
7	    out: Any
8	    src: Any
9	    queue: str = "sync"
10	class Stream:
11	    def __init__(self, tc, marks, ring=12, soft=3):
12	        self.tc, self.nc, self.marks, self.count = tc, tc.nc, marks, 0
13	        self.hard = cycle([tc.alloc_semaphore(f"stream_{n}") for n in range(ring)])
14	        self.soft = cycle([tc.alloc_semaphore(f"soft_{n}") for n in range(soft)])
15	    def load(self, loads, mark=None):
16	        for _, group in groupby(loads, key=lambda load: id(load.tile)):
17	            group = [(next(self.soft if load.queue == "gpsimd" else self.hard), load) for load in group]
18	            self.count += 1
19	            with self.tc.tile_critical(name=f"load_{self.count}", done={(sem, 16): [load.tile] for sem, load in group}):
20	                if mark is not None:
21	                    self.marks.hold(getattr(self.nc, group[0][1].queue), mark)
22	                for sem, load in group:
23	                    getattr(self.nc, load.queue).dma_start(out=load.out, in_=load.src).then_inc(sem, 16)
~~~

The log's printed lines 2 to 17 show a chain from I-1932 on, and stream.py:16-19 opens a critical section per group of consecutive loads of one tile. In tinymoe/plan.py:6-12 entries 1 and 4 share B, entries 0 and 3 share A. Which slot waits does the log list?

~~~text
$ grep -rnE 'tile slot|live tiles|I-(1891|1892|1913|1914|1915|1929|1930|1931|1932)\b.*(PE|lift|share|gate|Tile|completed|done)|(lift_339|gate_90|gate_99|gate_8[0-9]|gate_9[0-9])_' check.log
5758:Core 0 deadlocked waiting for tile slot share_342_1931 (space=PSUM, bytes=262144, tag=Some("share_342_banks_100")) in instruction I-1932
5759:Core 0 deadlocked waiting for tile slot gate_99_209 (space=SB, bytes=1572864, tag=Some("gate_99_arena_97")) in instruction I-3890
6870:I-414:  SP DMACopy out=[sym_ap(gate_90_200)] in=[sym_ap(tinymoe_w_gate)] queue=qSPDynamicHW mode=Copy oob_is_err=True cce_op=AluOpType.bypass single_packet=False ant_dge_precooked=True  update:S[stream_11]+=16 layer=timed_kernel
6871:I-415:  SP DMACopy no_sync_deps=[I-414] out=[sym_ap(gate_90_200)] in=[sym_ap(tinymoe_w_gate)] queue=qSPDynamicHW mode=Copy oob_is_err=True cce_op=AluOpType.bypass single_packet=False ant_dge_precooked=True  update:S[stream_0]+=16 layer=timed_kernel
6892:I-1223:  SP DMACopy no_sync_deps=[I-1222] out=[sym_ap(gate_87_197)] in=[sym_ap(tinymoe_w_gate)] queue=qSPDynamicHW mode=Copy oob_is_err=True cce_op=AluOpType.bypass single_packet=False ant_dge_precooked=True  update:S[stream_5]+=16 layer=timed_kernel
6893:I-1224:  SP DMACopy no_sync_deps=[I-1223] out=[sym_ap(gate_87_197)] in=[sym_ap(tinymoe_w_gate)] queue=qSPDynamicHW mode=Copy oob_is_err=True cce_op=AluOpType.bypass single_packet=False ant_dge_precooked=True  update:S[stream_6]+=16 layer=timed_kernel
6911:I-1482:  SP DMACopy out=[sym_ap(gate_93_203)] in=[sym_ap(tinymoe_w_gate)] queue=qSPDynamicHW mode=Copy oob_is_err=True cce_op=AluOpType.bypass single_packet=False ant_dge_precooked=True  update:S[stream_0]+=16 layer=timed_kernel
6912:I-1483:  SP DMACopy no_sync_deps=[I-1482] out=[sym_ap(gate_93_203)] in=[sym_ap(tinymoe_w_gate)] queue=qSPDynamicHW mode=Copy oob_is_err=True cce_op=AluOpType.bypass single_packet=False ant_dge_precooked=True  update:S[stream_1]+=16 layer=timed_kernel
6919:I-1875:  SP DMACopy out=[sym_ap(gate_96_206)] in=[sym_ap(tinymoe_w_gate)] queue=qSPDynamicHW mode=Copy oob_is_err=True cce_op=AluOpType.bypass single_packet=False ant_dge_precooked=True  update:S[stream_4]+=16 layer=timed_kernel
6920:I-1876:  SP DMACopy no_sync_deps=[I-1875] out=[sym_ap(gate_96_206)] in=[sym_ap(tinymoe_w_gate)] queue=qSPDynamicHW mode=Copy oob_is_err=True cce_op=AluOpType.bypass single_packet=False ant_dge_precooked=True  update:S[stream_5]+=16 layer=timed_kernel
6932:I-2239:  SP DMACopy no_sync_deps=[I-2238] out=[sym_ap(gate_99_209)] in=[sym_ap(tinymoe_w_gate)] queue=qSPDynamicHW mode=Copy oob_is_err=True cce_op=AluOpType.bypass single_packet=False ant_dge_precooked=True  update:S[stream_10]+=16 layer=timed_kernel
6933:I-2240:  SP DMACopy no_sync_deps=[I-2239] out=[sym_ap(gate_99_209)] in=[sym_ap(tinymoe_w_gate)] queue=qSPDynamicHW mode=Copy oob_is_err=True cce_op=AluOpType.bypass single_packet=False ant_dge_precooked=True  update:S[stream_11]+=16 layer=timed_kernel
6949:I-2288:  PE Matmult out=[sym_ap(lift_369_2281)] in=[sym_ap(hT_102_212), sym_ap(gate_96_206)] start_tensor_calc=True stop_tensor_calc=False tile_size=(128, 128) tile_position=(0, 0)  layer=timed_kernel
[cut]
~~~

Only share_342 and gate_99 wait for slots in the log's list (5758-5759); gate_99's wait follows, as gate_90 serves expert 1. far_out(0) takes bank 6 or 7 after scales. Do the sums takes in the tinymoe tokens file keep a bank across far_out(0)?

~~~text
$ cat -n src/tinymoe/tokens.py | sed -n '6,48p'
6	from src.tinymoe.config import EPS, EXPERTS, SOURCE_WIDTH, STEPS, TOKENS
7	SOURCE_STEPS = SOURCE_WIDTH // P
8	def flip_tokens(k, plan, before):
9	    for b, engine in enumerate(("act", "dve")):
10	        bank, mine = k.flips.take("flip", [P, SOURCE_STEPS // 2, TOKENS], BF16), range(b, SOURCE_STEPS, 2)
11	        flip(k.nc, bank, [before.near_out_rows[:, pair_columns(n)] for n in mine], k.consts.ident)
12	        for n in mine:
13	            gain, bias = norm_of(before, "m", n, pairs=True)
14	            scale_and_shift(k.nc, engine, plan.yT[:, n, :], bank[:, n // 2, :], gain, bias)
15	    for n in range(STEPS):
16	        engine = "act" if n % 4 == 3 else "dve"
17	        scaled(k.nc, engine, plan.hT[:, n, :], plan.yT[:, n % SOURCE_STEPS, :], plan.gain[:, n // 2, n % 2 : n % 2 + 1])
18	def scales(k, plan):
19	    nc = k.nc
20	    nc.scalar.activation(plan.squares[:], plan.yT[:], FN.Square)
21	    total = k.sums.take("squares", [TOKENS, 1], F32)
22	    chain(nc, total[:], [(plan.squares[:, n, :], k.consts.one[:]) for n in range(SOURCE_STEPS)])
23	    nc.vector.tensor_scalar(plan.scale[:], total[:], scalar1=1.0 / SOURCE_WIDTH, scalar2=EPS, op0=ALU.mult, op1=ALU.add)
24	    nc.gpsimd.tensor_tensor(plan.scale[:], plan.scale[:], k.consts.half[:TOKENS, :], ALU.pow)
25	    nc.vector.tensor_copy(plan.high[:], plan.scale[:])
26	    nc.vector.tensor_tensor(plan.low[:], plan.scale[:], plan.high[:], ALU.subtract)
27	    for n, part in enumerate((plan.high, plan.low)):
28	        nc.vector.tensor_scalar_mul(plan.scales[:, n, :], k.consts.ident[:TOKENS, :TOKENS], part[:])
29	def factors(k, plan):
30	    nc = k.nc
31	    both = [plan.scales[:, n, :] for n in range(2)]
32	    root = k.sums.take("root", [P, TOKENS], F32)
33	    chain(nc, root[:], [(k.consts.one[:TOKENS, :].to_broadcast([TOKENS, P]), scale) for scale in both])
34	    nc.vector.tensor_copy(plan.root[:], root[:])
35	    factor = k.sums.take("factor", [P, EXPERTS, TOKENS], F32)
36	    for x in range(EXPERTS):
37	        chain(nc, factor[:, x, :], [(plan.gates[:, x : x + 1].to_broadcast([TOKENS, P]), scale) for scale in both])
38	    nc.vector.tensor_copy(plan.factor[:], factor[:])
~~~

A patch can move near_part(0) ahead of lift(1, 0). The grep placed the longf areas at longf/plan.py:8-61. Which longf tiles lie on X_OWN, where the mix ring stands, and on GATHERED, and until which phase?

~~~text
$ cat -n src/longf/plan.py | sed -n '6,72p'
6	    def __init__(self, k):
7	        a = k.arena
8	        s = k.area(WEIGHTS2, X_OWN)
9	        self.w_qkv = s.take("w2_qkv", [P, STEPS, QKV], BF16, "load-attn2")
10	        self.w_o = s.take("w2_o", [P, STEPS, WIDTH], BF16, "load-ffn2")
11	        self.w_up = s.take("w2_up", [P, STEPS, HIDDEN_STEPS * P], BF16, "load-ffn2")
12	        self.w_down = s.take("w2_down", [P, HIDDEN_STEPS, WIDTH], BF16, "load-ffn2")
13	        s = k.area(BIASES, WORK)
14	        self.rows = s.take("rows", [ROWS, WIDTH], BF16, "load-ffn2")
15	        self.b_up = s.take("b_up", [HIDDEN_STEPS, P], BF16, "load-ffn2")
16	        self._attention(k)
17	        self._near(k)
18	        self._own(k)
19	    def _attention(self, k):
20	        s = k.area(EARLY, LATE)
21	        self.weights = s.ring("weights2", [P, 3, P], BF16, 4, "attn2-crit2")
22	        self.weightsT = s.ring("weights2T", [P, 3, P], BF16, 4, "attn2-crit2")
23	        self.small = s.ring("small2", [P, 4, HEADS], F32, 4, "attn2-crit2")
24	        self.qkv = s.take("qkv2", [P, TILES, QKV], BF16, "attn2-crit2")
25	        self.qkT = s.take("qk2T", [P, 2, TOKENS], BF16, "attn2-crit2")
26	        self.near_mask = s.take("near_mask", [NEAR, NEAR_TILES * P], BF16, "attn2-crit2")
27	        s = k.area(WORK, WORK_END - 1760)
28	        self.mix = s.take("mix2", [P, TOKENS], BF16, "attn2-ffn2")
29	        self.mix_all = s.take("mix2_all", [P, CORES, OWN], BF16, "attn2-ffn2")
30	        self.scored, self.weighted, self.flipped = {}, {}, {}
31	    def _near(self, k):
32	        a = k.arena
33	        s = k.area(LATE, LATE + 4096)
34	        self.xT = s.ring("x2T", [P, STEPS, P], BF16, 2, "attn2-crit2")
35	        self.last_xT = a.sbuf("last_x2T", [P, STEPS, P], BF16, WORK_END - 3296, "crit2")
36	        self.near_mix = s.take("near_mix", [P, NEAR], BF16, "attn2-crit2")
37	        self.near_owners = s.take("near_owners", [NEAR, NEAR_OWN], BF16, "attn2-crit2")
38	        self.picks = [s.take("pick", [P, NEAR], BF16, "attn2-crit2") for _ in range(2)]
39	        s = k.area(LATE + 4096, LATE + 8192)
40	        self.near_hidden = s.take("near_hidden", [P, HIDDEN_STEPS, NEAR], BF16, "crit2")
41	        self.near_midT = s.take("near_midT", [P, STEPS, NEAR], BF16, "crit2")
42	        self.near_wide = s.ring("near_wide", [NEAR, WIDTH], BF16, 1, "crit2")
43	        s = k.area(D + 3520, D + 8192)
44	        self.near_mix_all = s.take("near_mix_all", [P, CORES, NEAR], BF16, "load-crit2")
45	        self.near_parts = s.take("near_parts", [NEAR, WIDTH], BF16, "load-crit2")
46	        self.near_rows = s.take("near_rows", [NEAR_OWN, WIDTH], BF16, "crit2")
47	        self.near_out_rows = a.sbuf("near_out_rows", [NEAR, WIDTH], BF16, D, "load-crit2")
48	        s = k.area(D + 1536, D + 3520)
49	        self.norms = s.take("norms", [P, 2, HALF], BF16, "attn2-ffn2")
50	        self.params = s.take("params", [P, 2 * STEPS + 1, 8], F32, "attn2-ffn2")
51	        s = k.area(WORK_END - 1760, WORK_END - 128)
52	        self.scratch = s.ring("scratch2", [P, 24], F32, 2, "crit2-ffn2")
53	    def _own(self, k):
54	        s = k.area(X_OWN, Y_ALL)
55	        self.total = s.take("total2", [P, STEPS, OWN], BF16, "ffn2")
56	        self.midT = s.take("mid2T", [P, STEPS, OWN], BF16, "ffn2")
57	        s = k.area(WEIGHTS2, WEIGHTS2 + 4608)
58	        self.hidden = s.take("hidden2", [P, HIDDEN_STEPS, TOKENS], BF16, "ffn2-out")
59	        self.wide = s.take("wide2", [P, HALF], BF16, "ffn2-out")
60	        self.y = s.take("y2", [P, HALF], BF16, "ffn2-out")
61	        s = k.area(WEIGHTS2 + 4608, WEIGHTS2 + 13_824)
62	        self.part = [s.take("part2", [P, CORES, STEPS // 2, OWN], BF16, "moe") for _ in range(2)]
63	        s = k.area(GATHERED + 4096, GATHERED + 16_384)
64	        self.midT_all = s.take("mid2T_all", [P, CORES, STEPS, OWN], BF16, "ffn2")
65	        self.parts = [s.take("parts2", [P, CORES, STEPS // 2 * OWN], BF16, "ffn2") for _ in range(2)]
66	        s = k.area(GATHERED + 19_456, GATHERED + 20_480)
67	        self.x_own = s.take("x2_own", [P, HALF], BF16, "ffn2")
68	        self.eighth = s.take("b_down_eighth", [P, STEPS], F32, "ffn2")
~~~

The move of near_part(0) touches one line of src/score.py. What do the TINYMOE lines read, and which steps stand between links(0) and lift(1, 0)?

~~~text
$ cat -n src/score.py | sed -n '76,116p'
76	load_lift = step("load_lift")
77	load_lower = step("load_lower")
78	INTERNLM = (
79	    spread_gain(), wake(20), scale(0), flip(0), stats(0), load_w_o(), load_biases(), load_rows(), load_lift(1, 0),
80	    kv(0, 0), scale(1), flip(1), stats(1), kv(0, 1), raise_key(), turn_key(), scale(2), load_heads(), load_far(),
81	    kv(1, 0), kv(1, 1), flip_key(), flip(2), stats(2), q(1, 0), q(1, 1), scale(3), raise_heads(1), turn(1), kv(2, 0),
82	    flip(3), stats(3), kv(2, 1), flip_heads(1), q(2, 0), score(1), begin_weights(1), q(2, 1), raise_heads(2), end_weights(1), turn(2),
83	    kv(3, 0), late_consts(), kv(3, 1), flip_weights(1), scale(4), q(3, 0), flip_heads(2), mix(1), q(3, 1), raise_heads(3),
84	    score(2), begin_weights(2), turn(3), near_part(1, "act", "act"), square(4, 0), flip(4), flip_heads(3), end_weights(2), score(3),
85	    near_consts(), flip_weights(2, "act", "act"), begin_weights(3), kv(4, 0), mix(2), kv(4, 1), end_weights(3), flip_weights(3), near_part(2),
86	    square(4, 1), add_squares(4), mix(3), q(4, 0), near_part(3), q(4, 1), raise_heads(4), turn(4),
87	)
88	CROSSING = (
89	    near_sum(1), q(0, 0), near_sum(2), q(0, 1), raise_query(), near_sum(3), heads(1), heads(2), mark_sent(1), load_lift(1, 1, after=1),
90	    load_lift(0, 1),
91	    flip_heads(4), score(4), flip2(0), begin_weights(4), project2(0), flip2(1), flip_heads2(0), project2(1), flip_heads2(1), flip2(2),
92	    project2(2), flip_heads2(2),
93	)
94	LONGF = (
95	    near_attend(0), near_attend(1), near(0), wake(10), near_attend(2), near_attend(3), heads(3), mark_sent(2),
96	    load_lift(0, 0, after=2), load_lower(0), load_small(),
97	    end_weights(4), flip_weights(4), flip_rows(), mix(4), wake(8),
98	    near(1), near_part(4, "act", "act"), far_out(1), near(2), near(3), near(4), wake(4), near(5), near(6), heads(4),
99	    near_sum(4), turn_query(), flip_query(), weigh2(0), wake(8),
100	    near(7), mark_sent(3), load_lift(2, 1, after=3), load_lift(2, 0), far_out(2), flip2(3), project2(3), weigh2(1), flip_heads2(3),
101	    score(0), far_out(3), widen_gain(),
102	)
103	TINYMOE = (
104	    flip3(), flip_weights2(0), mix2(0), begin_weights(0), weigh2(2), flip_weights2(1), lift(0, 0), mix2(1), end_weights(0), lift(0, 1),
105	    flip_weights2(2), weigh2(3), mix2(2), lift(0, 2), flip_weights(0), lift(0, 3), flip_weights2(3), mix(0), heads(0), mix2(3), far_out(4),
106	    load_own(), links(0), own(0), load_lower(1), load_lift(3),
107	    load_lower(2), lift(1, 0), scales(), near_part(0), lift(1, 1), far_out(0), lift(1, 2), factors(), gate(0), lift(1, 3), gate(1),
108	    spread_norm(0), spread_norm(1), first_sum(), lower(0), lift(2, 0), lift(2, 1), own(1), lift(2, 2), lift(2, 3), own(2), mark_sent(6),
109	    load_lift(4, after=6), load_lower(3), load_lower(4), gate(2), lower(1), expert(3), own_lift(0), own_lift(1), own_lift(2),
110	    own_lower(0), own_lower(1), own_lower(2), own(3), own_lower(3), own_lower(4), own_lower(5), own(4), links(1), send_far(),
111	    store_near(1, 2, 3, 4), expert(4), own(5), store_far(), lower(4), finish(0), own(6), own(7), finish(1), finish(2),
112	)
~~~

tinymoe/tokens.py:18-38 reads each sums bank inside its step, so none of these sums banks spans far_out(0); longf/plan.py:54-56 puts total2 and mid2T on X_OWN, and in score.py:104-111 the likely writers own(2) and own(5) follow. Does moving near_part(0) before lift(1, 0) free the cycle and keep the outputs right?

The message says share_342 waits for bytes that lift_339 holds. lifts rotates through banks 2, 3, 4, 5 and parts through 4, 5 (program.py:20, 25). experts.py:10-14 takes a bank at quarters 0 and 2: lift(0, 0) takes 2, lift(0, 2) takes 3, lift(1, 0) takes 4. share_342 waits on lift_339's bytes, so near_part(0) opens on 4. score.py:107 puts it between lift(1, 0) and lift(1, 1). Its first matmul, I-1932, waits for lift_339's last users, lift(1, 1) and gate(1), yet lift(1, 1) stands behind it on the tensor engine. gate_99 follows: expert 4's matrix shares bytes with expert 1's gate_90, which lift(1, 1) still reads. The change's placement of near_part(0) set this off.

~~~diff
--- a/src/score.py
+++ b/src/score.py
@@ -104,7 +104,7 @@
     flip3(), flip_weights2(0), mix2(0), begin_weights(0), weigh2(2), flip_weights2(1), lift(0, 0), mix2(1), end_weights(0), lift(0, 1),
     flip_weights2(2), weigh2(3), mix2(2), lift(0, 2), flip_weights(0), lift(0, 3), flip_weights2(3), mix(0), heads(0), mix2(3), far_out(4),
     load_own(), links(0), own(0), load_lower(1), load_lift(3),
-    load_lower(2), lift(1, 0), scales(), near_part(0), lift(1, 1), far_out(0), lift(1, 2), factors(), gate(0), lift(1, 3), gate(1),
+    load_lower(2), near_part(0), lift(1, 0), scales(), lift(1, 1), far_out(0), lift(1, 2), factors(), gate(0), lift(1, 3), gate(1),
     spread_norm(0), spread_norm(1), first_sum(), lower(0), lift(2, 0), lift(2, 1), own(1), lift(2, 2), lift(2, 3), own(2), mark_sent(6),
     load_lift(4, after=6), load_lower(3), load_lower(4), gate(2), lower(1), expert(3), own_lift(0), own_lift(1), own_lift(2),
     own_lower(0), own_lower(1), own_lower(2), own(3), own_lower(3), own_lower(4), own_lower(5), own(4), links(1), send_far(),
~~~

The build likely schedules: near_part(0) uses banks 4 and 5 while lifts holds only 2 and 3, and its copies end before lift(1, 0) writes bank 4. The gate_99 wait should vanish with it. Outputs likely match the reference; the cross-core order of first_parts was not proved.

~~~text
tile_stack_internlm_longf_tinymoe.py: 40 modules, 1577 lines
Relative error of output 0 in the simulator: 3.739e-03
Relative error of output 1 in the simulator: 7.063e-03
Relative error of output 2 in the simulator: 8.037e-03
1 passed
~~~

## Why

In src/score.py the change put near_part(0) between lift(1, 0) and lift(1, 1). In program.py parts rotates through banks 4 and 5, lifts through 2 to 5; lift(1, 0), the third lifts take, gets bank 4. At the build, near_part(0)'s matmul I-1932 waited for tile share_342, on whose bytes lift_339 was live. Users of lift_339, lift(1, 1) and gate(1), stood later in the score, and check.log shows matmuls after I-1932 waiting for earlier ones to start. Moving near_part(0) before lift(1, 0), the single edit, made the check pass. The gate_99 wait was gone as well; no run separated it.

The failing order took parts banks between lift(1, 0) and gate(1), the first on the bytes of lift_339; the source before and the version that passed took none from parts there.

Read before the verdict: src/schedule.py:26-105, src/common/exchange.py:1-60, src/common/first.py:1-60, src/internlm/plan.py:14-72, src/tinymoe/plan.py:1-50, src/tinymoe/experts.py:1-60, src/common/arena.py:1-80.
